# Will this change to a Trainium2 kernel pass its check?

The kernel runs 3 model parts in a row (bertl, olmo1, exaone) on the 8 cores of one Trainium2 chip. It is written with Tile and Bass and kept as a source tree under src/, which a build step joins into one file. The check builds it, runs it in the instruction-level simulator with the race detector on, and compares the outputs with a reference. The source before the change passes.

## The change

~~~diff
--- a/src/bertl/close.py
+++ b/src/bertl/close.py
@@ -1,21 +1,24 @@
 from src.bertl.config import EPS, VECTORS, group, pieces
 from src.common import rows, shares, vectors
-from src.common.order import after, end
-def run(k, name):
-    nc, t, g = k.nc, k.t, group(name)
-    ve, pe = k.ve[3], k.pe[3]
-    bank, sbank = (k.bank[i] for i in ((0, 1) if name == "A" else (3, 4)))
-    z, y0, tmp = (t[f"b_{n}{name}"] for n in ("z", "y0", "st"))
-    got = [t[f"b_g{p}"] for p in pieces(name)]
+from src.common.order import end
+BANKS = {"A": (0, 1), "B": (3, 4)}
+def add(k, name):
+    nc, t, g, pe = k.nc, k.t, group(name), k.pe[3]
+    bank, got = k.bank[BANKS[name][0]], [t[f"b_g{p}"] for p in pieces(name)]
     with k.section(f"b_close{name}") as ends:
         nc.tensor.matmul(bank[:, 0 : g.width], t["ident"][:], t[f"b_x1{name}"][:], start=True, stop=False, skip_group_check=True)
         vectors.add(k, bank, t[f"b_vec{name}"][:, VECTORS.index("b_down"), :], g.parts, g.width)
         pe.up(shares.add(k, bank, g.tok, range(g.parts), g.width, got, begun=True)[1])
-        after(nc.vector, pe)
+        end(ends, pe, bank, *got, t["ident"], t["sel16"], t[f"b_x1{name}"], t[f"b_vec{name}"], t[f"sel{g.parts}"])
+def norm(k, name):
+    t, g, ve = k.t, group(name), k.ve[3]
+    bank, sbank = (k.bank[i] for i in BANKS[name])
+    z, y0, tmp = (t[f"b_{n}{name}"] for n in ("z", "y0", "st"))
+    with k.section(f"b_norm_m{name}") as ends:
         rowz = bank[:, 0 : g.width]
         mean, rstd = rows.stats(k, rowz, g, tmp[:], sbank, EPS)
         rows.apply(k, y0[:], rowz, mean, rstd, t[f"b_g_m{name}"][:], t[f"b_b_m{name}"][:], z[:])
         end(ends, ve, z, y0, tmp, bank, sbank, t[f"b_g_m{name}"], t[f"b_b_m{name}"], t["eps5"])
-        end(ends, pe, *got, t["ident"], t["sel16"], t[g.mean], t[f"b_x1{name}"], t[f"b_vec{name}"], t[f"sel{g.parts}"])
+        end(ends, k.pe[3], t[g.mean])
         end(ends, k.po[2], t["half"])
 
--- a/src/bertl/ffn.py
+++ b/src/bertl/ffn.py
@@ -1,29 +1,31 @@
-from src.bertl.config import group, pieces
+from src.bertl.config import group
 from src.common import shares
 from src.common.base import ACT, P
 from src.common.order import end
-def up(k, name):
+def up(k, name, half):
     nc, t, g = k.nc, k.t, group(name)
     made, done = k.pe[0], k.ac[0]
-    hid, xg, n, blocks = t[f"b_hid{name}"], t[f"b_xg{name}"], 8 * g.tok, g.width // P
-    tiles = [(q * blocks + b, b * P + q * g.tok) for b in range(blocks) for q in range(g.parts)]
-    with k.section(f"b_up{name}") as ends:
+    hid, xg, blocks = t[f"b_hid{name}"], t[f"b_xg{name}{half}"], g.width // P
+    tiles = [(q * blocks + b, (b * g.parts + q) * 32) for b in range(blocks) for q in range(g.parts)]
+    with k.section(f"b_up{name}{half}") as ends:
         for j in range(4):
+            bank = k.bank[j][:, 0:256]
             for i, (kt, at) in enumerate(tiles):
-                ins = nc.tensor.matmul(k.bank[j][:, 0:n], t["b_wup"][:, kt, j::4], xg[:, :, at : at + g.tok], start=i == 0, stop=i == len(tiles) - 1)
+                ins = nc.tensor.matmul(bank, t["b_wup"][:, kt, j::4], xg[:, :, at : at + 32], start=i == 0, stop=i == len(tiles) - 1)
                 if not i and not j:
                     k.pe[1].up(ins)
             made.up(ins)
             nc.scalar.wait_ge(made.sem, j + 1)
-            done.up(nc.scalar.activation(shares.by_piece(hid[:, j, :], g.tok // 16), shares.by_core(k.bank[j][:, 0:n], g.tok // 16), ACT.Gelu_apprx_tanh, bias=t["b_bup"][:, j : j + 1], scale=1.0))
+            done.up(nc.scalar.activation(shares.by_piece(hid[:, j, 256 * half : 256 * half + 256], 2), shares.by_core(bank, 2), ACT.Gelu_apprx_tanh, bias=t["b_bup"][:, j : j + 1], scale=1.0))
         end(ends, done, hid, t["b_bup"], *k.bank[0:4])
         end(ends, made, xg, t["b_wup"])
 def down(k, name, lo, hi):
-    t, g, jobs = k.t, group(name), []
+    t, jobs = k.t, []
     hid = t[f"b_hid{name}"]
-    for h, p in list(enumerate(pieces(name)))[lo:hi]:
+    for n in range(lo, hi):
+        h, c = n // 2, n % 2 * 512
         xs = [hid[:, j, h * P : h * P + P] for j in range(4)]
-        jobs += [(t[f"b_s{p}"], slice(c, c + 512), xs, [t["b_wdn"][:, j, c : c + 512] for j in range(4)]) for c in (0, 512)]
+        jobs.append((t[f"b_s{name}{h}"], slice(c, c + 512), xs, [t["b_wdn"][:, j, c : c + 512] for j in range(4)]))
     banks = [k.bank[i] for i in ((4, 5, 6, 7) if name == "A" else (3, 4, 7))]
     shares.make(k, f"b_down{name}{lo}", jobs, (t["b_wdn"], hid), banks, by_act=name == "B")
 
--- a/src/bertl/out.py
+++ b/src/bertl/out.py
@@ -40,9 +40,10 @@
         end(ends, k.po[2], t["half"])
 def flip(k, name, g):
     t, ve = k.t, k.ve[3]
-    flips, out = [k.bank[i] for i in BANKS[name][2:]], t[f"b_x1t{name}"]
+    flips, outs = [k.bank[i] for i in BANKS[name][2:]], [t[f"b_x1t{name}{h}"] for h in range(g.tok // 32)]
     with k.section(f"b_flip{name}") as ends:
-        rows.flip(k, out, t[f"b_x1{name}"][:], flips, g.width)
-        end(ends, ve, out, *flips)
+        for out, at in zip(outs, rows.flip(k, outs, t[f"b_x1{name}"][:], flips, g.width)):
+            end(ends, ve, out, at=at)
+        end(ends, ve, *flips)
         end(ends, k.pe[3], t[f"b_x1{name}"], t["ident"])
 
--- a/src/bertl/plan.py
+++ b/src/bertl/plan.py
@@ -29,9 +29,8 @@
             (f"b_st{n}", 98 * KB + (0 if a else 64), (P, 12), F32, "b_out", "o_out"),
             (f"b_y0{n}", 204 * KB + (0 if a else 1024), (P, g.width), BF, "b_close", "o_out"),
         ]
-    for n, at, to in (("A", 94 * KB + 512, 51), ("B", 95 * KB + 512, 59)):
-        width = 512 if n == "A" else 256
-        rows += [(f"b_x1t{n}", at, (P, width), BF, "b_out", "b_up"), (f"b_xg{n}", to * KB, (P, 8, width), BF, "b_out", "b_down")]
+    for i, n in enumerate(("A0", "A1", "B0")):
+        rows += [(f"b_x1t{n}", 94 * KB + 512 * (i + 1), (P, 256), BF, "b_out", "b_up"), (f"b_xg{n}", (51 + 4 * i) * KB, (P, 8, 256), BF, "b_out", "b_down")]
     for i, n in enumerate((*pieces("A"), *pieces("B"))):
         rows += [(f"b_{x}{n}", (at + 2 * i) * KB, (P, 1024), BF, "b_attend", last) for x, at, last in (("s", 69, "o_enter"), ("g", 81, "o_out" if n in pieces("B") else "b_close"))]
     return rows
--- a/src/common/rows.py
+++ b/src/common/rows.py
@@ -38,7 +38,7 @@
         ve.up(nc.vector.tensor_scalar(out, scratch, rstd, None, ALU.mult))
     else:
         ve.up(nc.vector.scalar_tensor_tensor(out, scratch, rstd, bias, ALU.mult, ALU.add))
-def flip(k, out, src, banks, width, step=1):
+def flip(k, outs, src, banks, width, step=1):
     nc, t, ve, pe = k.nc, k.t, k.ve[3], k.pe[3]
     n = width // len(banks)
     after(nc.tensor, ve)
@@ -49,7 +49,14 @@
             block = src[:, b::step] if step > 1 else src[:, b * 128 : b * 128 + 128]
             ins = nc.tensor.transpose(to[:, j * 128 : j * 128 + 128], block, t["ident"][:])
         pe.up(ins)
-    for i, bank in enumerate(banks):
-        nc.vector.wait_ge(pe.sem, pe.n - len(banks) + 1 + i)
-        ve.up(nc.vector.tensor_copy(out[:, i * n : i * n + n], bank[:].bitcast(src.dtype)[:, 0:n]))
+    made = []
+    for j, out in enumerate(outs):
+        for i, bank in enumerate(banks):
+            if not j:
+                nc.vector.wait_ge(pe.sem, pe.n - len(banks) + 1 + i)
+            have = bank[:].bitcast(src.dtype)[:, 0:n].rearrange("p (x h i) -> p h x i", h=len(outs), i=32)[:, j]
+            m = n // len(outs)
+            ve.up(nc.vector.tensor_copy(out[:, i * m : i * m + m].rearrange("p (x i) -> p x i", i=32), have))
+        made.append(ve.n)
+    return made
 
--- a/src/olmo1/attend.py
+++ b/src/olmo1/attend.py
@@ -79,7 +79,7 @@
         soft.expo(1)
         nc.scalar.wait_ge(mixed.sem, 2)
         kept.up(nc.scalar.copy(t["o_r"][:], ro))
-        end(ends, made, t["o_ng"], *(t[f"o_raw{n}"] for n in "qkv"), t["swap"], bank[3])
+        end(ends, made, t["o_ng0"], t["o_ng1"], *(t[f"o_raw{n}"] for n in "qkv"), t["swap"], bank[3])
         end(ends, mixed, t["o_qk0"], t["o_qk1"], t["o_v"], t["o_p"], t["o_pT"], t["o_inv"], t["ident"], t["causal"])
         end(ends, soft.exped, *bank[0:2], t["o_sm"])
         end(ends, soft.copied, bank[4])
@@ -94,7 +94,7 @@
         for v in range(2):
             ins = qkv.values(k, 1, v, k.bank[7])
         made.up(ins)
-        end(ends, made, t["o_ng"], *(t[f"o_raw{n}"] for n in "qkv"), k.bank[5], k.bank[7])
+        end(ends, made, t["o_ng1"], *(t[f"o_raw{n}"] for n in "qkv"), k.bank[5], k.bank[7])
 def second(k):
     nc, t, bank = k.nc, k.t, k.bank
     made, raw, turned = k.pe[3], k.ac[3], k.ve[4]
--- a/src/olmo1/enter.py
+++ b/src/olmo1/enter.py
@@ -15,8 +15,10 @@
 def flip(k):
     t, ve = k.t, k.ve[3]
     with k.section("o_enter_flip") as ends:
-        rows.flip(k, t["o_nt"], t["o_n0"][:], [k.bank[5], k.bank[6]], 512, step=4)
-        end(ends, ve, t["o_nt"], k.bank[5], k.bank[6])
+        outs = [t["o_nt0"], t["o_nt1"]]
+        for out, at in zip(outs, rows.flip(k, outs, t["o_n0"][:], [k.bank[5], k.bank[6]], 512, step=4)):
+            end(ends, ve, out, at=at)
+        end(ends, ve, k.bank[5], k.bank[6])
         end(ends, k.pe[3], t["ident"], t["o_n0"])
 def residual(k):
     nc, t = k.nc, k.t
--- a/src/olmo1/out.py
+++ b/src/olmo1/out.py
@@ -1,7 +1,7 @@
 from src.common import rows, shares, vectors
 from src.common.order import after, end
 from src.olmo1.config import EPS, G
-BANKS = {"A": (0, 1, 2, 5), "B": (6, 4, 7, 5)}
+BANKS = {"A": (0, 1, 2, 4), "B": (6, 4, 7, 5)}
 def project(k, name):
     t, jobs, mix = k.t, [], k.t[f"o_mixT{'AB'.index(name)}"]
     for h in range(2):
@@ -36,7 +36,7 @@
     t, ve = k.t, k.ve[3]
     flips, out = [k.bank[i] for i in BANKS[name][2:]], t[f"o_ht{name}"]
     with k.section(f"o_flip{name}") as ends:
-        rows.flip(k, out, t[f"o_h2{name}"][:], flips, 512, step=4)
+        rows.flip(k, [out], t[f"o_h2{name}"][:], flips, 512, step=4)
         end(ends, ve, out, *flips)
         end(ends, k.pe[3], t[f"o_h2{name}"], t["ident"])
 
--- a/src/olmo1/plan.py
+++ b/src/olmo1/plan.py
@@ -6,8 +6,8 @@
     rows += [(f"o_cs{i}", (9 + i) * KB, (P, 4, P), BF, "start", "o_enter") for i in range(2)]
     rows += [("vec_a", 11 * KB, (P, 4, 4), BF, "start", "b_flip"), ("cols", 205 * KB + 512, (P, 16), F32, "b_flip", "b_down")]
     rows += [("o_cst", 194 * KB, (P, 2, 512), BF, "o_enter", "o_qkv")]
-    rows += [("o_n0", 96 * KB, (P, 512), BF, "b_close", "o_enter"), ("o_nt", 97 * KB, (P, 512), BF, "b_close", "o_enter")]
-    rows += [("o_ng", 175 * KB, (P, 8, 512), BF, "o_enter", "o_qkv")]
+    rows += [("o_n0", 96 * KB, (P, 512), BF, "b_close", "o_enter"), *((f"o_nt{i}", 97 * KB + 512 * i, (P, 256), BF, "b_close", "o_enter") for i in range(2))]
+    rows += [(f"o_ng{i}", (175 + 4 * i) * KB, (P, 8, 256), BF, "o_enter", "o_qkv") for i in range(2)]
     rows += [("o_rope", 77 * KB, (P, 4, 2, 256), BF, "o_qkv", "o_attend")]
     rows += [(f"o_qk{h}", (188 + 2 * h) * KB, (P, 2, 512), BF, "o_qkv", "o_attend") for h in range(2)]
     rows += [("o_v", 192 * KB, (P, 4, 256), BF, "o_qkv", "o_attend")]
--- a/src/olmo1/qkv.py
+++ b/src/olmo1/qkv.py
@@ -1,16 +1,16 @@
 from src.common.base import ACT, ALU, P
 from src.olmo1.config import SCALE
-TILES = [(4 * q + b, b * 128 + q * 64) for b in range(4) for q in range(2)]
+TILES = [(4 * q + b, b * 64 + q * 32) for b in range(4) for q in range(2)]
 def project(k, g, h, bank):
     for i, n in enumerate("qk"):
         for j, (kt, at) in enumerate(TILES):
-            w, x = k.t[f"o_raw{n}"][:, kt, 128 * h : 128 * h + 128], k.t["o_ng"][:, :, at + 32 * g : at + 32 * g + 32]
+            w, x = k.t[f"o_raw{n}"][:, kt, 128 * h : 128 * h + 128], k.t[f"o_ng{g}"][:, :, at : at + 32]
             ins = k.nc.tensor.matmul(bank[:, 256 * i : 256 * i + 256], w, x, start=not i and not j, stop=j == 7, skip_group_check=True)
     return ins
 def values(k, g, v, bank):
     for j, (kt, at) in enumerate(TILES):
         for r in range(4):
-            x = k.t["o_ng"][:, 4 * v + r, at + 32 * g : at + 32 * g + 32]
+            x = k.t[f"o_ng{g}"][:, 4 * v + r, at : at + 32]
             to = bank[32 * r : 32 * r + 32, v * 256 : v * 256 + 256]
             ins = k.nc.tensor.matmul(to, x, k.t["o_rawv"][:, kt, :], start=not v and not j, stop=j == 7, skip_group_check=True)
     return ins
--- a/src/schedule.py
+++ b/src/schedule.py
@@ -35,7 +35,7 @@
     bridge(k, 7, 14)
     b_flip.run(k)
     out, got = ({n: [t[f"b_{x}{p}"] for p in pieces(n)] for n in "AB"} for x in "sg")
-    with meeting(k, [*got["A"], *got["B"], t["b_xgA"], t["b_xgB"]], sems=4) as m:
+    with meeting(k, [*got["A"], *got["B"], *(t[f"b_xg{c}"] for c in ("A0", "A1", "B0"))], sems=5) as m:
         b_attend.run(k)
         b_out.project(k, "A")
         scatter(m, 0, got["A"], out["A"])
@@ -44,93 +44,100 @@
         o_tables.columns(k)
         b_out.spread(k, ("g_a", "b_a"))
         b_out.residual(k)
-        e_loads.past(k, "k", 0, 2, gate=(k.pe[0], 1))
         bridge(k, 5, 8)
         b_out.add(k, "A")
         b_out.norm(k, "A", A)
         b_out.add(k, "B")
         b_out.flip(k, "A", A)
-        gather(m, 2, t["b_xgA"][:], t["b_x1tA"][:])
+        for i in range(2):
+            gather(m, 2 + i, t[f"b_xgA{i}"][:], t[f"b_x1tA{i}"][:])
         b_out.norm(k, "B", B)
         b_out.flip(k, "B", B)
-        gather(m, 3, t["b_xgB"][:], t["b_x1tB"][:])
+        gather(m, 4, t["b_xgB0"][:], t["b_x1tB0"][:])
     b_out.spread(k, ("g_m", "b_m"))
     o_fold.run(k, "q")
     bridge(k, 3, 6)
     o_loads.projections(k, "kv", gate=(k.pe[1], 1))
-    e_loads.past(k, "k", 2, 3)
-    with meeting(k, [*got["A"], *got["B"], t["o_ng"]], sems=4) as m:
-        b_ffn.up(k, "A")
-        for i in (0, 2):
-            b_ffn.down(k, "A", i, i + 2)
-            scatter(m, i // 2, got["A"][i : i + 2], out["A"][i : i + 2])
-        b_ffn.up(k, "B")
-        o_fold.run(k, "k")
+    e_loads.past(k, "k", 0, 3)
+    with meeting(k, [*got["A"], t["o_ng0"], t["o_ng1"]], sems=4) as m:
+        b_ffn.up(k, "A", 0)
+        b_ffn.up(k, "A", 1)
+        for i in range(2):
+            b_ffn.down(k, "A", 4 * i, 4 * i + 4)
+            scatter(m, i, got["A"][2 * i : 2 * i + 2], out["A"][2 * i : 2 * i + 2])
+        b_ffn.up(k, "B", 0)
         o_loads.output(k, gate=(k.pe[3], 1))
-        e_loads.past(k, "k", 3, 4)
-        b_close.run(k, "A")
+        o_loads.hidden(k, "g", (0,))
+        b_close.add(k, "A")
         b_ffn.down(k, "B", 0, 1)
+        b_close.norm(k, "A")
+        b_ffn.down(k, "B", 1, 3)
         o_enter.norm(k)
-        b_ffn.down(k, "B", 1, 2)
+        b_ffn.down(k, "B", 3, 4)
         o_enter.flip(k)
-        gather(m, 3, t["o_ng"][:], t["o_nt"][:])
-        scatter(m, 2, got["B"], out["B"])
+        for i in range(2):
+            gather(m, 2 + i, t[f"o_ng{i}"][:], t[f"o_nt{i}"][:])
+    o_fold.run(k, "k")
     o_fold.run(k, "v")
     o_tables.run(k)
     o_enter.residual(k)
-    bridge(k, 7, 24)
+    bridge(k, 7, 16)
 def olmo1(k):
     t = k.t
     o_loads.gain(k)
-    o_loads.hidden(k, "g", range(6), gate=(k.pe[3], 1))
+    o_loads.hidden(k, "g", range(1, 8), gate=(k.pe[3], 1))
     out, got = ({n: [t[f"o_{x}{n}{h}"] for h in range(2)] for n in "AB"} for x in "sg")
     late = {i: o_attend.Late(k, i) for i in (2, 3)}
-    with meeting(k, [*got["A"], *got["B"], t["o_hgA"]], sems=3) as m:
+    share, late_share = ([t[f"b_{x}{p}"] for p in pieces("B")] for x in "sg")
+    with meeting(k, [*got["A"], *got["B"], t["o_hgA"], *late_share], sems=4) as m:
+        scatter(m, 3, late_share, share)
         o_attend.first(k)
         o_out.project(k, "A")
         scatter(m, 0, got["A"], out["A"])
         o_attend.rest(k)
-        e_keys.run(k, 0, 2)
-        o_attend.second(k)
-        e_keys.run(k, 2, 4)
-        late[2].score()
         o_out.spread(k)
-        o_loads.hidden(k, "g", (6, 7), gate=(k.pe[1], 1))
+        e_keys.run(k, 0, 4)
+        e_loads.past(k, "k", 3, 4, gate=(k.pe[1], 1))
         o_out.add(k, "A")
         o_out.norm(k, "A")
         o_out.flip(k, "A")
         gather(m, 2, t["o_hgA"][:], t["o_htA"][:])
-        late[2].turn()
-        b_close.run(k, "B")
-        e_keys.run(k, 4, 6)
-        late[2].mix()
-        e_keys.run(k, 6, 8)
-        late[3].score()
+        o_attend.second(k)
+        e_keys.run(k, 4, 8, by_act=True)
         o_loads.hidden(k, "u", range(8), gate=(k.pe[0], 1))
         o_loads.down(k, 2, 8)
         o_ffn.gates(k, 0, 1)
+        b_close.add(k, "B")
+        b_close.norm(k, "B")
+        late[2].score()
+        o_ffn.gates(k, 1, 3)
+        late[2].turn()
+        late[3].score()
+        o_ffn.gates(k, 3, 4)
+        late[2].mix()
         late[3].turn()
-        o_ffn.gates(k, 1, 2)
+        o_ffn.gates(k, 4, 5)
         late[3].mix()
-        o_ffn.gates(k, 2, 3)
+        o_ffn.gates(k, 5, 6)
         o_out.project(k, "B")
         scatter(m, 1, got["B"], out["B"])
     y0 = {n: k.nc.dram_tensor(f"y0{n}", [8, 128, g.width], BF) for n, g in GROUPS}
-    o_ffn.gates(k, 3, 7)
+    o_ffn.gates(k, 6, 8)
     e_attend.clear(k)
+    o_ffn.ups(k, 0, 3)
     o_out.add(k, "B")
     o_loads.down(k, 0, 2)
     e_loads.queries(k)
     e_loads.past(k, "v", 0, 4)
     with meeting(k, [t["o_hgB"], *y0.values()]) as m:
-        o_ffn.gates(k, 7, 8)
+        o_ffn.ups(k, 3, 4)
         o_out.norm(k, "B")
-        o_ffn.ups(k, 0, 2)
+        o_ffn.ups(k, 4, 6)
         o_out.flip(k, "B")
         gather(m, 0, t["o_hgB"][:], t["o_htB"][:])
         for i, n in enumerate("AB"):
             gather(m, 1 + i, y0[n][:, :, :], t[f"b_y0{n}"][:])
-        o_ffn.ups(k, 2, 8)
+        o_ffn.ups(k, 6, 8)
     store_y0(k, y0)
 def shares_of(k, name):
     return ([[k.t[f"o_d{x}{name}{h}{i}"] for h in range(2)] for i in range(3)] for x in "sg")
@@ -182,30 +189,31 @@
     e_out.add_norm(k, "a", True)
     o_ffn.gate_up(k, "B", 13, 14)
     e_out.flip(k)
-    o_ffn.gate_up(k, "B", 14, 15)
+    o_ffn.gate_up(k, "B", 14, 16)
     e_ffn.run(k)
-    o_ffn.gate_up(k, "B", 15, 16)
     send, recv = shares_of(k, "B")
     with meeting(k, [*sum(recv, []), t["e_parts1"], t["o_allA"], *(t[f"o_allB{i}"] for i in range(3))], sems=8) as m:
+        o_ffn.down(k, "B", 0)
+        scatter(m, 0, recv[0], send[0])
+        send_rows(k, m, 4)
+        store_rows(k, "A")
+        o_ffn.down(k, "B", 1)
+        scatter(m, 1, recv[1], send[1])
         e_out.partial(k, "m", [f"e_wd{i}" for i in range(4)], "e_hid")
         gather_rows(m, 3, t["e_parts1"][:], t["e_part"][:])
-        send_rows(k, m, 4)
-        store_rows(k, "A")
-        o_ffn.down(k, "B", 0)
-        scatter(m, 0, recv[0], send[0])
-        e_out.total(k, "m", "e_parts1")
-        o_ffn.down(k, "B", 1)
-        scatter(m, 1, recv[1], send[1])
-        e_out.add_norm(k, "m", False)
         o_close.run(k, "B", (0,))
+        send_rows(k, m, 5, 0)
+        store_rows(k, "B", 0)
         o_ffn.down(k, "B", 2)
         scatter(m, 2, recv[2], send[2])
+        o_close.run(k, "B", (1,))
+        send_rows(k, m, 6, 1)
+        store_rows(k, "B", 1)
+        e_out.total(k, "m", "e_parts1")
+        e_out.add_norm(k, "m", False)
+        o_close.run(k, "B", (2,))
+        send_rows(k, m, 7, 2)
         for q in range(4):
             k.stores.put(k.outs[2][:, q * 512 : q * 512 + 512], t["e_xb"][32 * q : 32 * q + 16, :])
-        send_rows(k, m, 5, 0)
-        store_rows(k, "B", 0)
-        for i in (1, 2):
-            o_close.run(k, "B", (i,))
-            send_rows(k, m, 5 + i, i)
-            store_rows(k, "B", i)
+        store_rows(k, "B", 2)
 
~~~

## Review

The diff moves b_x1tA, b_x1tB and b_xgA, b_xgB into three pieces and re-places the calls in src/schedule.py. Which tiles does src/bertl/plan.py place near 51, 59, 94 and 95 KB, and between which sections does each tile live?

~~~text
$ cat -n src/bertl/plan.py | sed -n '1,40p'
1	from src.bertl.config import GROUPS, SPREAD, pieces
2	from src.common.arena import KB
3	from src.common.base import BF, F32, P
4	def table():
5	    rows = [(f"b_x{i}", (99 + 2 * i) * KB, (P, 1024), BF, "start", "b_flip") for i in range(6)]
6	    rows += [(f"b_xt{b}", (111 + 6 * b) * KB, (P, 8, 384), BF, "b_flip", "b_attend") for b in range(2)]
7	    rows += [(f"b_w{n}", (123 + 2 * i) * KB, (P, 8, P), BF, "start", "b_attend") for i, n in enumerate("qkv")]
8	    for b in range(2):
9	        rows += [(f"b_{n}t{b}", 129 * KB + 768 * (2 * i + b), (P, 384), BF, "b_qkv", "b_attend") for i, n in enumerate("qk")]
10	        rows += [(f"b_v{b}", 132 * KB + 768 * b, (P, 3, P), BF, "b_qkv", "b_attend")]
11	        rows += [(f"b_r{b}", 145 * KB + 512 + 768 * b, (P, 384), BF, "b_attend", "b_attend")]
12	        rows += [(f"b_pT{b}", 136 * KB + 512 + 4608 * b, (P, 2, 3, 384), BF, "b_attend", "b_attend")]
13	    rows += [("b_p", 133 * KB + 512, (P, 2, 2, 384), BF, "b_attend", "b_attend"), ("b_sm", 192 * KB + 512, (P, 2, 4), F32, "b_attend", "b_attend"), ("b_inv", 192 * KB + 544, (P, 6, 2), BF, "b_attend", "b_attend")]
14	    rows += [("b_wo", 147 * KB, (P, 1024), BF, "start", "b_out")]
15	    for i, n in enumerate(SPREAD):
16	        rows += [(f"b_{n}A", (183 + i) * KB, (P, 512), BF, "b_attend", "b_close"), (f"b_{n}B", 15 * KB + 512 * i, (P, 256), BF, "b_attend", "o_out")]
17	    rows += [("b_vecA", 3 * KB, (2, 6, 512), BF, "start", "b_close"), ("b_vecB", 12 * KB, (4, 6, 256), BF, "start", "o_out")]
18	    rows += [("b_xo", 189 * KB, (96, 1024), BF, "start", "b_out")]
19	    rows += [(f"b_b{n}", 192 * KB + 32 * i, (P, 4 if n == "up" else 1), F32, "start", "b_down") for i, n in enumerate(("q", "k", "up"))]
20	    rows += [("b_bv", 192 * KB + 256, (P, P), BF, "start", "b_attend")]
21	    rows += [("b_mixT", 199 * KB + 512, (P, 6, P), BF, "b_attend", "b_out")]
22	    rows += [("b_wup", 35 * KB, (P, 8, 512), BF, "start", "b_down"), ("b_wdn", 43 * KB, (P, 4, 1024), BF, "start", "o_enter")]
23	    for n, g in GROUPS:
24	        a = n == "A"
25	        rows += [
26	            (f"b_z{n}", (195 if a else 17) * KB, (P, g.width), F32, "b_out", "b_close" if a else "o_out"),
27	            (f"b_hid{n}", (63 if a else 67) * KB, (P, 4, 8 * g.tok), BF, "b_up", "b_down" if a else "o_enter"),
28	            (f"b_x1{n}", 93 * KB + (0 if a else 1024), (P, g.width), BF, "b_out", "o_out"),
29	            (f"b_st{n}", 98 * KB + (0 if a else 64), (P, 12), F32, "b_out", "o_out"),
30	            (f"b_y0{n}", 204 * KB + (0 if a else 1024), (P, g.width), BF, "b_close", "o_out"),
31	        ]
32	    for n, at, to in (("A", 94 * KB + 512, 51), ("B", 95 * KB + 512, 59)):
33	        width = 512 if n == "A" else 256
34	        rows += [(f"b_x1t{n}", at, (P, width), BF, "b_out", "b_up"), (f"b_xg{n}", to * KB, (P, 8, width), BF, "b_out", "b_down")]
35	    for i, n in enumerate((*pieces("A"), *pieces("B"))):
36	        rows += [(f"b_{x}{n}", (at + 2 * i) * KB, (P, 1024), BF, "b_attend", last) for x, at, last in (("s", 69, "o_enter"), ("g", 81, "o_out" if n in pieces("B") else "b_close"))]
37	    return rows
~~~

The old rows place b_xgA at 51 KB, b_xgB at 59 KB, and the b_s shares of group B after those of A from 69 KB, with last phase o_enter. The diff now scatters those B shares inside olmo1 of src/schedule.py. How does that file order its phases, meetings and bridges?

~~~text
$ cat -n src/schedule.py | sed -n '1,80p'
1	from src.bertl import attend as b_attend, close as b_close, ffn as b_ffn, flip as b_flip, loads as b_loads, out as b_out
2	from src.bertl import plan as b_plan
3	from src.bertl.config import A, B, GROUPS, pieces
4	from src.common import consts
5	from src.common.base import BF
6	from src.common.exchange import gather, gather_rows, meeting, scatter
7	from src.common.first import Stores
8	from src.common.warm import bridge
9	from src.exaone import attend as e_attend, ffn as e_ffn, keys as e_keys, loads as e_loads, out as e_out
10	from src.exaone import plan as e_plan, qkv as e_qkv
11	from src.olmo1 import attend as o_attend, close as o_close, enter as o_enter, ffn as o_ffn, fold as o_fold, loads as o_loads, out as o_out
12	from src.olmo1 import plan as o_plan, qkv as o_qkv, tables as o_tables
13	from src.olmo1.config import PARTS
14	LIFE = ["start", "b_flip", "b_qkv", "b_attend", "b_out", "b_up", "b_down", "b_close", "o_enter", "o_qkv", "o_attend", "o_out", "e_keys"]
15	LIFE += ["o_ffnA", "o_closeA", "e_qkv", "e_attend", "e_flip", "e_mix", "e_out", "e_norm", "e_ffn", "e_close", "o_upB", "o_downB", "o_closeB", "end"]
16	def place(k, arena):
17	    for table in (consts.table("start", "end"), b_plan.table(), o_plan.table(), e_plan.table()):
18	        arena.place(table, LIFE)
19	def run(k):
20	    bertl(k)
21	    olmo1(k)
22	    group_b(k)
23	def bertl(k):
24	    t = k.t
25	    b_loads.first(k)
26	    k.stores = Stores(k)
27	    consts.make(k.nc, t)
28	    b_loads.vectors(k)
29	    o_loads.first(k)
30	    e_loads.first(k)
31	    e_qkv.tables(k)
32	    b_loads.hidden(k, gate=(k.pe[2], 3))
33	    b_loads.own(k)
34	    o_loads.projections(k, "q")
35	    bridge(k, 7, 14)
36	    b_flip.run(k)
37	    out, got = ({n: [t[f"b_{x}{p}"] for p in pieces(n)] for n in "AB"} for x in "sg")
38	    with meeting(k, [*got["A"], *got["B"], t["b_xgA"], t["b_xgB"]], sems=4) as m:
39	        b_attend.run(k)
40	        b_out.project(k, "A")
41	        scatter(m, 0, got["A"], out["A"])
42	        b_out.project(k, "B")
43	        scatter(m, 1, got["B"], out["B"])
44	        o_tables.columns(k)
45	        b_out.spread(k, ("g_a", "b_a"))
46	        b_out.residual(k)
47	        e_loads.past(k, "k", 0, 2, gate=(k.pe[0], 1))
48	        bridge(k, 5, 8)
49	        b_out.add(k, "A")
50	        b_out.norm(k, "A", A)
51	        b_out.add(k, "B")
52	        b_out.flip(k, "A", A)
53	        gather(m, 2, t["b_xgA"][:], t["b_x1tA"][:])
54	        b_out.norm(k, "B", B)
55	        b_out.flip(k, "B", B)
56	        gather(m, 3, t["b_xgB"][:], t["b_x1tB"][:])
57	    b_out.spread(k, ("g_m", "b_m"))
58	    o_fold.run(k, "q")
59	    bridge(k, 3, 6)
60	    o_loads.projections(k, "kv", gate=(k.pe[1], 1))
61	    e_loads.past(k, "k", 2, 3)
62	    with meeting(k, [*got["A"], *got["B"], t["o_ng"]], sems=4) as m:
63	        b_ffn.up(k, "A")
64	        for i in (0, 2):
65	            b_ffn.down(k, "A", i, i + 2)
66	            scatter(m, i // 2, got["A"][i : i + 2], out["A"][i : i + 2])
67	        b_ffn.up(k, "B")
68	        o_fold.run(k, "k")
69	        o_loads.output(k, gate=(k.pe[3], 1))
70	        e_loads.past(k, "k", 3, 4)
71	        b_close.run(k, "A")
72	        b_ffn.down(k, "B", 0, 1)
73	        o_enter.norm(k)
74	        b_ffn.down(k, "B", 1, 2)
75	        o_enter.flip(k)
76	        gather(m, 3, t["o_ng"][:], t["o_nt"][:])
77	        scatter(m, 2, got["B"], out["B"])
78	    o_fold.run(k, "v")
79	    o_tables.run(k)
80	    o_enter.residual(k)
~~~

The B shares concern bytes as well: the diff shows o_rope at 77 KB from o_qkv on. Which definitions in src/common place tiles by phase, open sections and order a tile's next reader?

~~~text
$ grep -rnE '^def |^class |^    def |PHASES|tile_critical|release|free' src/common
src/common/first.py:1:class Stores:
src/common/first.py:2:    def __init__(self, k):
src/common/first.py:4:    def put(self, out, src):
src/common/warm.py:3:def fill(k, bank, n):
src/common/warm.py:9:def bridge(k, bank, n):
src/common/arena.py:4:class Arena:
src/common/arena.py:5:    def __init__(self, k, stack):
src/common/arena.py:10:    def place(self, table, life):
src/common/arena.py:19:def _product(shape):
src/common/shares.py:2:def by_core(x, n):
src/common/shares.py:4:def by_piece(x, n):
src/common/shares.py:6:def make(k, name, jobs, tensors, banks, by_act=False):
src/common/shares.py:7:    nc, freed = k.nc, []
src/common/shares.py:13:                nc.tensor.wait_ge(*freed[n - len(banks)])
src/common/shares.py:19:            freed.append((by.sem, by.up(copy(out[:, cols], bank[:]))))
src/common/shares.py:22:def add(k, bank, tok, parts, width, pieces, begun, at=0):
src/common/stream.py:4:def slices(dst, src):
src/common/stream.py:13:class Stream:
src/common/stream.py:14:    def __init__(self, k):
src/common/stream.py:17:    def feed(self, name, loads, queue=None, gate=None):
src/common/stream.py:22:            with self.k.tc.tile_critical(name=f"{name}{i}", done=done):
src/common/stream.py:32:def by_four(w):
src/common/order.py:2:class Count:
src/common/order.py:3:    def __init__(self, tc, name):
src/common/order.py:5:    def up(self, ins, by=1):
src/common/order.py:9:class Kit:
src/common/order.py:10:    def __init__(self, tc, ins, outs):
src/common/order.py:17:    def section(self, name):
src/common/order.py:21:        with self.tc.tile_critical(name=name, done=done):
src/common/order.py:28:def end(ends, count, *tensors, at=None):
src/common/order.py:30:def after(engine, count):
src/common/rows.py:6:class Group:
src/common/rows.py:11:    def mean(self):
src/common/rows.py:13:def stats(k, z, g, tmp, bank, eps):
src/common/rows.py:32:def apply(k, out, z, mean, rstd, gain, bias, scratch):
src/common/rows.py:41:def flip(k, out, src, banks, width, step=1):
src/common/consts.py:19:def table(first, last):
src/common/consts.py:21:def make(nc, t):
src/common/consts.py:22:    def fill(name, value):
src/common/consts.py:24:    def bands(name, steps, value):
(58 lines in all)
~~~

LIFE in src/schedule.py lines 14-15 orders phases by name: o_enter comes before o_qkv. The grep named Arena.place at src/common/arena.py line 10 and the section code in order.py. How does place decide which slots overlap, and does it use only LIFE or the order of accesses?

~~~text
$ cat -n src/common/arena.py | sed -n '1,30p'
1	from src.common.base import BF, F32, P
2	KB = 1024
3	SIZE = 207 * KB
4	class Arena:
5	    def __init__(self, k, stack):
6	        self.k, nc = k, k.nc
7	        stack.enter_context(nc.sbuf_tensor("arena", [P, SIZE // 4], F32))
8	        self.base, self.placed = nc.sbuf_base - SIZE, []
9	        k.bank = [nc.alloc_psum_tensor(f"bank{i}", [P, 512], F32) for i in range(8)]
10	    def place(self, table, life):
11	        for name, at, shape, dtype, first, last in table:
12	            size = (2 if dtype == BF else 4) * _product(shape[1:])
13	            a, b = life.index(first), life.index(last)
14	            assert at % 32 == 0 and at + size <= SIZE and a <= b, name
15	            for other, lo, hi, c, d in self.placed:
16	                assert at >= hi or at + size <= lo or a > d or b < c, f"{name} meets {other}"
17	            self.placed.append((name, at, at + size, a, b))
18	            self.k.t[name] = self.k.nc.alloc_sbuf_tensor_at(name, list(shape), dtype, offset=self.base + at)
19	def _product(shape):
20	    n = 1
21	    for s in shape:
22	        n *= s
23	    return n
~~~

Which lines of src mention o_rope, b_s shares, o_ng and the piece names?

~~~text
$ grep -rnE 'o_rope|b_ng|o_ng|o_nt|b_s\{|\(f?"[a-z_{}A-Za-z0-9]+", \(?(69|7[0-9]|8[0-9]|9[0-9]) ?[*+]|def pieces|e_k[a-z]*\{?' src
src/olmo1/plan.py:9:    rows += [("o_n0", 96 * KB, (P, 512), BF, "b_close", "o_enter"), ("o_nt", 97 * KB, (P, 512), BF, "b_close", "o_enter")]
src/olmo1/plan.py:10:    rows += [("o_ng", 175 * KB, (P, 8, 512), BF, "o_enter", "o_qkv")]
src/olmo1/plan.py:11:    rows += [("o_rope", 77 * KB, (P, 4, 2, 256), BF, "o_qkv", "o_attend")]
src/olmo1/plan.py:24:    rows += [(f"o_wd{j}", (99 + 4 * j) * KB, (P, 2048), BF, "o_ffnA", "o_downB") for j in range(8)]
src/olmo1/plan.py:26:    rows += [("o_u", 196 * KB, (P, 512), F32, "o_out", "e_keys")]
src/olmo1/plan.py:35:            (f"o_hg{n}", (184 if i else 167) * KB, (P, 8, 512), BF, "e_keys" if i else "o_out", "o_upB" if i else "o_ffnA"),
src/olmo1/plan.py:40:        rows += [(f"o_allB{i}", (59 + 8 * i) * KB, (P, 8, 512), BF, "o_downB", "end"), (f"o_y1B{i}", (83 + i) * KB, (P, 512), BF, "o_downB", "end")]
src/olmo1/enter.py:18:        rows.flip(k, t["o_nt"], t["o_n0"][:], [k.bank[5], k.bank[6]], 512, step=4)
src/olmo1/enter.py:19:        end(ends, ve, t["o_nt"], k.bank[5], k.bank[6])
src/olmo1/attend.py:82:        end(ends, made, t["o_ng"], *(t[f"o_raw{n}"] for n in "qkv"), t["swap"], bank[3])
src/olmo1/attend.py:88:        end(ends, turned, t["o_rope"], t["o_cst"])
src/olmo1/attend.py:97:        end(ends, made, t["o_ng"], *(t[f"o_raw{n}"] for n in "qkv"), k.bank[5], k.bank[7])
src/olmo1/attend.py:114:        end(ends, turned, t["o_rope"], t["o_cst"], t["o_qk0"], t["o_qk1"], bank[3], bank[5])
src/olmo1/qkv.py:7:            w, x = k.t[f"o_raw{n}"][:, kt, 128 * h : 128 * h + 128], k.t["o_ng"][:, :, at + 32 * g : at + 32 * g + 32]
src/olmo1/qkv.py:13:            x = k.t["o_ng"][:, 4 * v + r, at + 32 * g : at + 32 * g + 32]
src/olmo1/qkv.py:19:        count.up(k.nc.scalar.activation(k.t["o_rope"][:, ring, i, :], bank[:, 256 * i : 256 * i + 256], ACT.Copy, scale=scale))
src/olmo1/qkv.py:21:    return k.nc.tensor.matmul(bank[:], k.t["swap"][:], k.t["o_rope"][:, ring, :, :].rearrange("p n c -> p (n c)"), start=True, stop=True)
src/olmo1/qkv.py:25:    a, b = t["o_rope"][:, 2, :, :], t["o_rope"][:, 3, :, :]
src/olmo1/qkv.py:26:    count.up(nc.vector.tensor_tensor(a, t["o_rope"][:, ring, :, :], cos, ALU.mult))
src/main.py:15:def tile_stack_bertl_olmo1_exaone_kernel(tc, ins, outs):
src/bertl/config.py:10:def pieces(name):
src/bertl/plan.py:5:    rows = [(f"b_x{i}", (99 + 2 * i) * KB, (P, 1024), BF, "start", "b_flip") for i in range(6)]
src/bertl/plan.py:28:            (f"b_x1{n}", 93 * KB + (0 if a else 1024), (P, g.width), BF, "b_out", "o_out"),
src/bertl/plan.py:29:            (f"b_st{n}", 98 * KB + (0 if a else 64), (P, 12), F32, "b_out", "o_out"),
src/bertl/plan.py:32:    for n, at, to in (("A", 94 * KB + 512, 51), ("B", 95 * KB + 512, 59)):
src/bertl/ffn.py:26:        jobs += [(t[f"b_s{p}"], slice(c, c + 512), xs, [t["b_wdn"][:, j, c : c + 512] for j in range(4)]) for c in (0, 512)]
src/bertl/out.py:19:        jobs += [(t[f"b_s{p}"], slice(c, c + 512), [x], [t["b_wo"][:, c : c + 512]]) for c in (0, 512)]
src/schedule.py:9:from src.exaone import attend as e_attend, ffn as e_ffn, keys as e_keys, loads as e_loads, out as e_out
src/schedule.py:14:LIFE = ["start", "b_flip", "b_qkv", "b_attend", "b_out", "b_up", "b_down", "b_close", "o_enter", "o_qkv", "o_attend", "o_out", "e_keys"]
src/schedule.py:62:    with meeting(k, [*got["A"], *got["B"], t["o_ng"]], sems=4) as m:
src/schedule.py:76:        gather(m, 3, t["o_ng"][:], t["o_nt"][:])
src/schedule.py:93:        e_keys.run(k, 0, 2)
src/schedule.py:95:        e_keys.run(k, 2, 4)
src/schedule.py:105:        e_keys.run(k, 4, 6)
src/schedule.py:107:        e_keys.run(k, 6, 8)
src/exaone/plan.py:5:    rows += [(f"e_kp{i}", (19 + 4 * i) * KB, (P, 4, 8, 64), BF, "b_up", "e_keys") for i in range(4)]
src/exaone/plan.py:6:    rows += [(f"e_kT{i}", (3 + 4 * i) * KB, (P, 4, 512), BF, "e_keys", "e_attend") for i in range(4)]
src/exaone/plan.py:17:    rows += [("e_kn", 201 * KB + 928, (P, 16), BF, "e_attend", "e_attend"), ("e_rs", 201 * KB + 960, (P, 2), F32, "e_qkv", "e_qkv")]
src/exaone/attend.py:17:        ve.up(nc.vector.tensor_copy(t["e_kn"][:], banks[0][:, 64 : 64 + B]))
src/exaone/attend.py:19:        end(ends, ve, t["e_kn"], t["e_qb"], k.bank[5])
(48 lines in all)
~~~

Arena.place compares byte ranges and positions in LIFE, not the accesses. The o_rope row spans 77 to 81 KB (4 x 2 x 256 x 2 bytes) and b_s pieces number 4 and 5 of line 36 would lie at 77 and 79 KB. What do all lines of src/common/exchange.py do with sources, semaphores and completion in meeting, scatter and gather?

~~~text
$ grep -rnE . src/common/exchange.py
1:from contextlib import contextmanager
2:from src.common.base import GROUP
3:@contextmanager
4:def meeting(k, recvs, stream=None, sems=None):
5:    with k.tc.collective(replica_groups=GROUP, shared_outs=[r[:] for r in recvs], sems=sems or len(recvs), stream=stream) as cc:
6:        yield cc
7:def scatter(cc, i, recvs, sends):
8:    n = 0
9:    for recv, send in zip(recvs, sends):
10:        n += cc.remote_dma_broadcast_einops(recv[:], send[:], remote_sem=cc.sems[i], rearrange="R (S i) f -> S (R i) f", sizes={"i": 16})
11:    cc.wait_inc(cc.sems[i], n, acquire=[recv[:] for recv in recvs])
12:def gather(cc, i, recv, send):
13:    to = "S p R f" if recv.shape[1] == 8 else "S R p f"
14:    n = cc.remote_dma_broadcast_einops(recv, send, remote_sem=cc.sems[i], repeat="R p f -> " + to)
15:    cc.wait_inc(cc.sems[i], n, acquire=[recv])
16:def gather_rows(cc, i, recv, send):
17:    n = 0
18:    for q in range(4):
19:        n += cc.remote_dma_broadcast_einops(recv[:, q, :], send[32 * q : 32 * q + 16, :], remote_sem=cc.sems[i], repeat="R i f -> S (R i) f")
20:    cc.wait_inc(cc.sems[i], n, acquire=[recv])
~~~

The 77 KB bytes have a second side: src/olmo1/attend.py and qkv.py write o_rope. On which bank and with which waits does first write it, and what do rest and second hold?

~~~text
$ cat -n src/olmo1/attend.py | sed -n '58,118p'
58	        for h in range(2):
59	            nc.vector.wait_ge(raw.sem, 3 + 2 * h)
60	            if h:
61	                after(nc.vector, turned)
62	            qkv.turn(k, 0, h, bank[h], h, turned, (made.sem, 3 + h))
63	        soft.best(0)
64	        soft.best(1)
65	        for u in range(2):
66	            soft.inverse(u)
67	            copy(k, soft, u, u)
68	        nc.vector.wait_ge(kept.sem, 1)
69	        nc.vector.wait_ge(mixed.sem, 3)
70	        scale(k, 0, po, scaled)
71	        raw.up(nc.scalar.activation(t["junk"][:], t["half"][:], ACT.Exp))
72	        end(ends, raw, t["junk"], t["half"])
73	        for h in range(2):
74	            nc.scalar.wait_ge(made.sem, 1 + h)
75	            qkv.keep(k, bank[h], h, raw)
76	        nc.scalar.wait_ge(made.sem, 5)
77	        raw.up(nc.scalar.copy(t["o_v"][:, 0:2, :], bank[2][:].rearrange("p (t c) -> p t c", t=2)))
78	        soft.expo(0)
79	        soft.expo(1)
80	        nc.scalar.wait_ge(mixed.sem, 2)
81	        kept.up(nc.scalar.copy(t["o_r"][:], ro))
82	        end(ends, made, t["o_ng"], *(t[f"o_raw{n}"] for n in "qkv"), t["swap"], bank[3])
83	        end(ends, mixed, t["o_qk0"], t["o_qk1"], t["o_v"], t["o_p"], t["o_pT"], t["o_inv"], t["ident"], t["causal"])
84	        end(ends, soft.exped, *bank[0:2], t["o_sm"])
85	        end(ends, soft.copied, bank[4])
86	        end(ends, soft.recip, t["o_sm"])
87	        end(ends, kept, bank[2])
88	        end(ends, turned, t["o_rope"], t["o_cst"])
89	        end(ends, scaled, t["o_mixT0"], t["o_r"], bank[6])
90	def rest(k):
91	    t, made = k.t, k.pe[3]
92	    with k.section("o_rest") as ends:
93	        made.up(qkv.project(k, 1, 1, k.bank[5]))
94	        for v in range(2):
95	            ins = qkv.values(k, 1, v, k.bank[7])
96	        made.up(ins)
97	        end(ends, made, t["o_ng"], *(t[f"o_raw{n}"] for n in "qkv"), k.bank[5], k.bank[7])
98	def second(k):
99	    nc, t, bank = k.nc, k.t, k.bank
100	    made, raw, turned = k.pe[3], k.ac[3], k.ve[4]
101	    with k.section("o_second") as ends:
102	        for h in range(2):
103	            qkv.keep(k, bank[3 + 2 * h], h, raw)
104	            after(nc.tensor, raw)
105	            made.up(qkv.swap(k, bank[3 + 2 * h], h))
106	        raw.up(nc.scalar.copy(t["o_v"][:, 2:4, :], bank[7][:].rearrange("p (t c) -> p t c", t=2)))
107	        for h in range(2):
108	            nc.vector.wait_ge(raw.sem, 2 + 2 * h)
109	            if h:
110	                after(nc.vector, turned)
111	            qkv.turn(k, 1, h, bank[3 + 2 * h], h, turned, (made.sem, 1 + h))
112	        end(ends, made, t["swap"])
113	        end(ends, raw, t["o_v"], bank[7])
114	        end(ends, turned, t["o_rope"], t["o_cst"], t["o_qk0"], t["o_qk1"], bank[3], bank[5])
115	class Late:
116	    def __init__(self, k, i):
117	        self.k, self.i = k, i
118	        self.a, self.b, self.to = ((3, 5, 4), (3, 5, 7))[i - 2]
~~~

The diff writes order through end with at= and section. How do Count, Kit.section, end and after in src/common/order.py turn these into done marks for tile_critical?

~~~text
$ grep -rnE . src/common/order.py
1:from contextlib import contextmanager
2:class Count:
3:    def __init__(self, tc, name):
4:        self.sem, self.n, self.past = tc.alloc_semaphore(name), 0, 0
5:    def up(self, ins, by=1):
6:        ins.then_inc(self.sem, by)
7:        self.n += by
8:        return self.n
9:class Kit:
10:    def __init__(self, tc, ins, outs):
11:        self.tc, self.nc, self.ins, self.outs = tc, tc.nc, ins, outs
12:        for name, n in (("pe", 4), ("ac", 4), ("ve", 5), ("po", 3)):
13:            setattr(self, name, [Count(tc, f"{name}{i}") for i in range(n)])
14:        self.counts = [*self.pe, *self.ac, *self.ve, *self.po]
15:        self.t = {}
16:    @contextmanager
17:    def section(self, name):
18:        for c in self.counts:
19:            c.past, c.n = c.past + c.n, 0
20:        ends, done = [], {}
21:        with self.tc.tile_critical(name=name, done=done):
22:            yield ends
23:            for c in self.counts:
24:                if c.n:
25:                    done[c.sem, c.n] = []
26:            for c, n, tensors in ends:
27:                done.setdefault((c.sem, n), []).extend(x[:] for x in tensors)
28:def end(ends, count, *tensors, at=None):
29:    ends.append((count, count.n if at is None else at, tensors))
30:def after(engine, count):
31:    engine.wait_ge(count.sem, count.n)
~~~

exchange.py passes sources straight to the remote copy, so the 77 KB hazard is open until the library is read. A second one: e_kT2 and e_kT3 lie at 11 to 19 KB (exaone plan line 6), over b_vecB at 12 KB, b_*B at 15 KB and b_zB at 17 KB, and e_keys.run(k, 4, 8) now precedes b_close.add B. Which e_kT does each step of src/exaone/keys.py write?

~~~text
$ grep -rnE . src/exaone/keys.py
1:from src.common.base import BF, P
2:from src.common.order import end
3:def run(k, lo, hi, by_act=False):
4:    nc, t = k.nc, k.t
5:    flipped, by_ve, by_ac, freed = k.pe[0], k.ve[0], k.ac[0], {}
6:    banks = [k.bank[i] for i in (1, 2, 4, 0)]
7:    with k.section(f"e_keys{lo}") as ends:
8:        for u in range(lo, hi):
9:            bank = banks[u % 4][:].bitcast(BF)
10:            if u >= lo + 4:
11:                nc.tensor.wait_ge(*freed[u - 4])
12:            for i in range(8):
13:                src = t[f"e_kp{u // 2}"][:, 2 * (u % 2) + i // 4, 2 * (i % 4) : 2 * (i % 4) + 2, :].rearrange("p c e -> p (c e)")
14:                ins = nc.tensor.transpose(bank[:, i * P : (i + 1) * P], src, t["ident"][:])
15:            made = flipped.up(ins)
16:            out = t[f"e_kT{u // 2}"][:, 2 * (u % 2) : 2 * (u % 2) + 2, :].rearrange("p b s -> p (b s)")
17:            engine, copy, by = (nc.scalar, nc.scalar.copy, by_ac) if by_act or u % 2 else (nc.vector, nc.vector.tensor_copy, by_ve)
18:            engine.wait_ge(flipped.sem, made)
19:            freed[u] = by.sem, by.up(copy(out, bank))
20:            end(ends, by, t[f"e_kT{u // 2}"], banks[u % 4])
21:            end(ends, flipped, t[f"e_kp{u // 2}"])
22:        end(ends, flipped, t["ident"])
~~~

keys.py line 16 answers it: steps 4 and 5 write e_kT2 (11 to 15 KB), steps 6 and 7 e_kT3 (15 to 19 KB). b_vecB (12 to 15 KB) is read by b_close.add B only after e_keys.run(k, 4, 8) in the new order. Which library lines report a read of bytes that another tensor has since written?

~~~text
$ grep -rnE '(another|other|different|newer) (tensor|tile)|[Oo]verwritten|[Uu]nwritten|[Ss]tale|[Uu]ninit|[Cc]lobber|last.writer' lib/concourse
(library or docs, not printed)
~~~

That pattern named check_uninitialized_reads at lib/concourse/timeline_sim.py line 176. The kind of failure is open. Do the docs say how overlapping allocations from alloc_sbuf_tensor_at are ordered?

~~~text
$ grep -rnE 'alloc_sbuf_tensor_at|overlap.*(tensor|tile|alloc|address|byte)|uninitiali[sz]ed|same (bytes|memory|address)|another tensor|alias|shared_outs|(bytes|memory).*(owner|owned|written by)' docs
(library or docs, not printed)
~~~

docs/trainium-docs/programming-models/02-tile.md line 154 says that tensors which alloc_sbuf_tensor_at placed on shared bytes under different names are aliases, and that outside a section's body and at its edges Tile orders accesses to them as it orders overlapping accesses to one tensor. The keys and the close are separate sections, so the overwrite is likely ordered, not racing. b_zB (F32, 17 to 18 KB) is also placed over e_kT3. Does rows.apply or stats write F32 scratch there, and which lines read e_kT and b_vec?

~~~text
$ grep -rnE 'scratch|e_kT|b_vec|b_z\{|def (stats|apply)|ve\.up\(nc\.vector|vectors\.(add|spread)|b_g_m|finite|e_p\b|e_sc' src
src/olmo1/tables.py:6:        ve.up(nc.vector.tensor_copy(t["cols"][:], t["vec_a"][:].rearrange("p q b -> p (q b)")))
src/olmo1/tables.py:21:        ve.up(nc.vector.tensor_copy(cst[64:128, 1, :], bank[64:128, 512:1024]))
src/olmo1/close.py:19:        ve.up(nc.vector.tensor_tensor(target(k, name, parts[0])[rows, :], bank[rows, :], t[f"o_x1{name}"][rows, :], ALU.add))
src/olmo1/enter.py:11:        ve.up(nc.vector.tensor_scalar(n0[:], y[:], mean, rstd, ALU.subtract, ALU.mult))
src/olmo1/out.py:20:    vectors.spread(k, "o_spread", [(k.t["o_gm"], k.t["o_vec"], k.t["o_vec"][:], G.parts)], (7,))
src/bertl/flip.py:22:                by_ve.up(nc.vector.tensor_copy(target(k, i), src))
src/bertl/close.py:12:        vectors.add(k, bank, t[f"b_vec{name}"][:, VECTORS.index("b_down"), :], g.parts, g.width)
src/bertl/close.py:17:        rows.apply(k, y0[:], rowz, mean, rstd, t[f"b_g_m{name}"][:], t[f"b_b_m{name}"][:], z[:])
src/bertl/close.py:18:        end(ends, ve, z, y0, tmp, bank, sbank, t[f"b_g_m{name}"], t[f"b_b_m{name}"], t["eps5"])
src/bertl/close.py:19:        end(ends, pe, *got, t["ident"], t["sel16"], t[g.mean], t[f"b_x1{name}"], t[f"b_vec{name}"], t[f"sel{g.parts}"])
src/bertl/plan.py:17:    rows += [("b_vecA", 3 * KB, (2, 6, 512), BF, "start", "b_close"), ("b_vecB", 12 * KB, (4, 6, 256), BF, "start", "o_out")]
src/bertl/plan.py:26:            (f"b_z{n}", (195 if a else 17) * KB, (P, g.width), F32, "b_out", "b_close" if a else "o_out"),
src/bertl/loads.py:26:            k.nc.gpsimd.dma_start(out=k.t[f"b_vec{n}"][:, i, :], in_=k.ins[f"bertl_{v}"][:].rearrange("(q c) -> q c", q=g.parts))
src/bertl/attend.py:83:            out_ve.up(nc.vector.tensor_scalar(t[f"b_qt{b}"][:], bank[6 if b else 5][:, 0:384], t["b_bq"][:], 0.125, ALU.add, ALU.mult))
src/bertl/attend.py:86:            out_ve.up(nc.vector.tensor_tensor(t[f"b_v{b}"][:], bank[6 if b else 7][:, 0:384].rearrange("p (i c) -> p i c", i=3), t["b_bv"][:].unsqueeze(1).to_broadcast([P, 3, P]), ALU.add))
src/bertl/out.py:12:            made.up(vectors.add(k, bank, t[f"b_vec{name}"][:, VECTORS.index("b_o"), :], g.parts, g.width))
src/bertl/out.py:13:            end(ends, made, bank, t[f"b_vec{name}"], t[f"sel{g.parts}"])
src/bertl/out.py:28:    jobs = [(k.t[f"b_{v}{n}"], k.t[f"b_vec{n}"], k.t[f"b_vec{n}"][:, VECTORS.index(v), :], g.parts) for v in names for n, g in GROUPS]
src/bertl/out.py:29:    vectors.spread(k, "b_spread" + names[0], jobs, (4, 5))
src/common/rows.py:13:def stats(k, z, g, tmp, bank, eps):
src/common/rows.py:16:    ve.up(nc.vector.bn_stats(st, z))
src/common/rows.py:18:    ve.up(nc.vector.bn_aggr(mv, st))
src/common/rows.py:20:    ve.up(nc.vector.scalar_tensor_tensor(mv[:, 1:2], mv[:, 0:1], mv[:, 0:1], mv[:, 1:2], ALU.mult, ALU.add))
src/common/rows.py:24:    ve.up(nc.vector.tensor_tensor(m, bank[:, 0:2], t[eps][:], ALU.add))
src/common/rows.py:26:    ve.up(nc.vector.tensor_tensor(sq, m[:, 0:1], m[:, 0:1], ALU.mult))
src/common/rows.py:28:    ve.up(nc.vector.tensor_scalar(r, m[:, 1:2], sq, EPS[eps], ALU.subtract, ALU.max))
src/common/rows.py:32:def apply(k, out, z, mean, rstd, gain, bias, scratch):
src/common/rows.py:34:    ve.up(nc.vector.scalar_tensor_tensor(scratch, z, mean, gain, ALU.subtract, ALU.mult))
src/common/rows.py:38:        ve.up(nc.vector.tensor_scalar(out, scratch, rstd, None, ALU.mult))
src/common/rows.py:40:        ve.up(nc.vector.scalar_tensor_tensor(out, scratch, rstd, bias, ALU.mult, ALU.add))
src/common/rows.py:54:        ve.up(nc.vector.tensor_copy(out[:, i * n : i * n + n], bank[:].bitcast(src.dtype)[:, 0:n]))
src/exaone/plan.py:6:    rows += [(f"e_kT{i}", (3 + 4 * i) * KB, (P, 4, 512), BF, "e_keys", "e_attend") for i in range(4)]
src/exaone/plan.py:20:    rows += [("e_pn", 203 * KB + 704, (16, P), BF, "e_flip", "e_mix"), *((f"e_p{i}", (204 - 39 * i) * KB, (P, 4, P), BF, "e_attend", "e_flip") for i in range(2))]
src/exaone/ffn.py:19:        ve.up(nc.vector.tensor_tensor(t["e_hid"][:, :, 0:B], banks["u"][:, 0:64].rearrange("p (j i) -> p j i", i=B), t["e_sg"][:], ALU.mult))
src/exaone/attend.py:17:        ve.up(nc.vector.tensor_copy(t["e_kn"][:], banks[0][:, 64 : 64 + B]))
src/exaone/attend.py:30:    with k.section("e_scores") as ends:
src/exaone/attend.py:37:                    nc.tensor.matmul(both[par][quad(c), :], qb[e, 4 * c + i, :], t[f"e_kT{c}"][e, i, :], start=i == 0, stop=i == 3)
src/exaone/attend.py:44:        ve.up(nc.vector.tensor_reduce(best, both[0][:], X, ALU.max, negate=True))
src/exaone/attend.py:45:        ve.up(nc.vector.tensor_reduce(other, both[1][:], X, ALU.max, negate=True))
src/exaone/attend.py:47:        ve.up(nc.vector.tensor_scalar(tmp, last[:, 0:1], -1.0, best, ALU.mult, ALU.min))
(69 lines in all)
~~~

The grep shows that rows.apply writes the scratch (rows.py line 34), which close.py passes as F32 b_zB at 17 to 18 KB, and src/exaone/attend.py line 37 later reads e_kT3 from 15 to 19 KB. The earlier overwrite is decisive: e_kT2 covers b_vecB before it is read. How does the check report this?

## Verdict

1. In olmo1 the change runs e_keys.run(k, 4, 8) before b_close.add B and norm B. Before, b_close.run B stood after key steps 0 to 3 and ahead of steps 4 to 7.
2. keys.py line 19 writes e_kT{u // 2}. By exaone plan line 6, e_kT2 lies at 3 + 8 = 11 to 15 KB and e_kT3 at 15 to 19 KB.
3. b_vecB lies at 12 to 15 KB (bertl plan line 17), the spread B vectors start at 15 KB (line 16), b_zB at 17 KB (line 26), each until o_out. close.py reads b_vecB, b_g_mB and b_b_mB, now after the keys replaced their bytes. The old order ran the close first.
4. Arena.place compares LIFE names, where o_out precedes e_keys, so its assertion does not see the new call order. By 02-tile.md line 154 accesses to such aliases are ordered at the edges of sections; the keys come first in the new call order, so the close likely reads after them. A race is unlikely.
5. norm B then writes F32 scratch over part of e_kT3, read at exaone/attend.py line 37. Wrong or non-finite values would follow if the first read is not reported.
6. o_rope (77 to 81 KB) over the late B shares: the alias rule likely orders it; the collective's release of its sources was not read, so this is open. The new banks, the gathers and the semaphore numbers of the meetings are also open.
7. The replaced b_vecB bytes weigh most: a read of SBUF that is now another tensor's.

Forecast: bad read.

## The check

~~~text
tile_stack_bertl_olmo1_exaone.py: 41 modules, 1795 lines
E   concourse.bass_interp.WorkerFailure: Worker process crashed during simulation: 1 (exit code 1), 2 (exit code 1), 3 (exit code 1), 4 (exit code 1), 5 (exit code 1), 6 (exit code 1), 7 (exit code 1), 8 (exit code 1)
E   Worker 1 raised RuntimeError: Attempt to read data for sbuf tensor timed_kernel/b_x1B_158 (id: 71) accessed memory that's potentially conflicting with
E     - timed_kernel/o_wu6_228 (debug: Some(OpDebugInfo(OpDebugInfoData { op_name: None, tensorizer_id: None, filename: Some("tile_stack_bertl_olmo1_exaone.py"), lineno: Some(32), bass_funcname: Some("common_arena__Arena.place"), kernel_name: Some("test_tile_stack_bertl_olmo1_exaone:timed_kernel"), 
E    [len(self.mem_ids) = 258]
E   caused by RuntimeError: in instruction I-2415: OpDebugInfo(OpDebugInfoData { op_name: None, tensorizer_id: None, filename: Some("tile_stack_bertl_olmo1_exaone.py"), lineno: Some(573), bass_funcname: Some("bertl_close__add"), kernel_name: Some("test_tile_stack_bertl_olmo1_exaone:timed_kernel"), 
E   (The other workers' errors are in this exception's `raised`, and on stderr.)
1 failed
~~~

## Finding the cause

The run stopped in bertl_close add on a read of b_x1B whose bytes were last written through o_wu6, a tile that the key hazard did not include. Where does the olmo1 plan place o_wu, o_wd, o_wg and the tiles of ffn, and which of them meet 12 to 20 KB or 89 to 99 KB?

~~~text
$ cat -n src/olmo1/plan.py | sed -n '1,45p'
1	from src.common.arena import KB
2	from src.common.base import BF, F32, P
3	def table():
4	    rows = [(f"o_raw{n}", at * KB, (P, 16, 256), BF, first, "o_qkv") for n, at, first in (("q", 155, "start"), ("k", 139, "b_up"), ("v", 147, "b_up"))]
5	    rows += [("o_fold", 163 * KB, (P, 4, 256), F32, "b_out", "b_down")]
6	    rows += [(f"o_cs{i}", (9 + i) * KB, (P, 4, P), BF, "start", "o_enter") for i in range(2)]
7	    rows += [("vec_a", 11 * KB, (P, 4, 4), BF, "start", "b_flip"), ("cols", 205 * KB + 512, (P, 16), F32, "b_flip", "b_down")]
8	    rows += [("o_cst", 194 * KB, (P, 2, 512), BF, "o_enter", "o_qkv")]
9	    rows += [("o_n0", 96 * KB, (P, 512), BF, "b_close", "o_enter"), *((f"o_nt{i}", 97 * KB + 512 * i, (P, 256), BF, "b_close", "o_enter") for i in range(2))]
10	    rows += [(f"o_ng{i}", (175 + 4 * i) * KB, (P, 8, 256), BF, "o_enter", "o_qkv") for i in range(2)]
11	    rows += [("o_rope", 77 * KB, (P, 4, 2, 256), BF, "o_qkv", "o_attend")]
12	    rows += [(f"o_qk{h}", (188 + 2 * h) * KB, (P, 2, 512), BF, "o_qkv", "o_attend") for h in range(2)]
13	    rows += [("o_v", 192 * KB, (P, 4, 256), BF, "o_qkv", "o_attend")]
14	    rows += [("o_p", 184 * KB, (P, 2, 2, 512), BF, "o_attend", "o_attend"), ("o_pT", 163 * KB, (P, 2, 2, 512), BF, "o_attend", "o_attend")]
15	    rows += [(f"o_mixT{i}", (198 + i) * KB, (P, 2, 256), BF, "o_attend", "o_out") for i in range(2)]
16	    rows += [("o_r", 201 * KB, (P, 2, 256), BF, "o_attend", "o_attend")]
17	    rows += [("o_sm", 205 * KB + 704, (P, 2, 4), F32, "o_attend", "o_attend"), ("o_inv", 205 * KB + 736, (P, 2, 2), BF, "o_attend", "o_attend")]
18	    rows += [("o_st0", 205 * KB + 768, (P, 12), F32, "b_close", "o_enter")]
19	    rows += [("o_wo", 131 * KB, (P, 2, 2048), BF, "b_out", "o_out")]
20	    for n, x, at in (("A", "s", (123, 127)), ("A", "g", (107, 111)), ("B", "s", (147, 151)), ("B", "g", (99, 103))):
21	        rows += [(f"o_{x}{n}{h}", at[h] * KB, (P, 2048), BF, "o_attend", "o_out") for h in range(2)]
22	    rows += [(f"o_wg{i}", (35 + 4 * i) * KB, (P, 2, 1024), BF, "o_qkv", "o_upB") for i in range(8)]
23	    rows += [(f"o_wu{i}", (67 + 4 * i) * KB, (P, 2, 1024), BF, "o_ffnA", "o_upB") for i in range(8)]
24	    rows += [(f"o_wd{j}", (99 + 4 * j) * KB, (P, 2048), BF, "o_ffnA", "o_downB") for j in range(8)]
25	    rows += [("o_gm", 183 * KB, (P, 512), BF, "o_attend", "o_out"), ("o_vec", 200 * KB, (4, 512), BF, "o_qkv", "o_out"), ("o_hid", 131 * KB, (P, 8, 256), BF, "o_ffnA", "o_downB")]
26	    rows += [("o_u", 196 * KB, (P, 512), F32, "o_out", "e_keys")]
27	    rows += [("o_sgA", 163 * KB, (P, 8, 256), BF, "o_ffnA", "o_ffnA")]
28	    rows += [("o_sg", 163 * KB, (P, 2, 256), BF, "o_closeA", "o_upB")]
29	    for i, n in enumerate("AB"):
30	        rows += [
31	            (f"o_yd{n}", (202 + i) * KB, (P, 512), BF, "o_enter", "o_out"),
32	            (f"o_x1{n}", (175 + 2 * i) * KB, (P, 512), F32, "o_out", "o_close" + n),
33	            (f"o_h2{n}", (179 + i) * KB, (P, 512), BF, "o_out", "o_ffnA"),
34	            (f"o_ht{n}", (181 + i) * KB, (P, 512), BF, "o_out", "o_ffnA"),
35	            (f"o_hg{n}", (184 if i else 167) * KB, (P, 8, 512), BF, "e_keys" if i else "o_out", "o_upB" if i else "o_ffnA"),
36	            (f"o_st{n}", 205 * KB + 832 + 64 * i, (P, 12), F32, "o_out", "o_out"),
37	        ]
38	    rows += [("o_y1A", 164 * KB, (P, 512), BF, "o_closeA", "end"), ("o_allA", 51 * KB, (P, 8, 512), BF, "o_downB", "end")]
39	    for i in range(3):
40	        rows += [(f"o_allB{i}", (59 + 8 * i) * KB, (P, 8, 512), BF, "o_downB", "end"), (f"o_y1B{i}", (83 + i) * KB, (P, 512), BF, "o_downB", "end")]
41	        for n, first, last in (("A", "o_ffnA", "o_closeA"), ("B", "o_downB", "o_closeB")):
42	            rows += [(f"o_d{x}{n}{h}{i}", (base + 4 * h + (0, 2, 3)[i]) * KB, (P, 512 if i else 1024), BF, first, last) for x, base in (("s", 135), ("g", 143)) for h in range(2)]
43	    return rows
~~~

The o_wu6 bytes overlap b_x1B. What is the changed order in olmo1 between the loads, the keys and b_close, with their gates?

~~~text
$ cat -n src/schedule.py | sed -n '56,135p'
56	        gather(m, 4, t["b_xgB0"][:], t["b_x1tB0"][:])
57	    b_out.spread(k, ("g_m", "b_m"))
58	    o_fold.run(k, "q")
59	    bridge(k, 3, 6)
60	    o_loads.projections(k, "kv", gate=(k.pe[1], 1))
61	    e_loads.past(k, "k", 0, 3)
62	    with meeting(k, [*got["A"], t["o_ng0"], t["o_ng1"]], sems=4) as m:
63	        b_ffn.up(k, "A", 0)
64	        b_ffn.up(k, "A", 1)
65	        for i in range(2):
66	            b_ffn.down(k, "A", 4 * i, 4 * i + 4)
67	            scatter(m, i, got["A"][2 * i : 2 * i + 2], out["A"][2 * i : 2 * i + 2])
68	        b_ffn.up(k, "B", 0)
69	        o_loads.output(k, gate=(k.pe[3], 1))
70	        o_loads.hidden(k, "g", (0,))
71	        b_close.add(k, "A")
72	        b_ffn.down(k, "B", 0, 1)
73	        b_close.norm(k, "A")
74	        b_ffn.down(k, "B", 1, 3)
75	        o_enter.norm(k)
76	        b_ffn.down(k, "B", 3, 4)
77	        o_enter.flip(k)
78	        for i in range(2):
79	            gather(m, 2 + i, t[f"o_ng{i}"][:], t[f"o_nt{i}"][:])
80	    o_fold.run(k, "k")
81	    o_fold.run(k, "v")
82	    o_tables.run(k)
83	    o_enter.residual(k)
84	    bridge(k, 7, 16)
85	def olmo1(k):
86	    t = k.t
87	    o_loads.gain(k)
88	    o_loads.hidden(k, "g", range(1, 8), gate=(k.pe[3], 1))
89	    out, got = ({n: [t[f"o_{x}{n}{h}"] for h in range(2)] for n in "AB"} for x in "sg")
90	    late = {i: o_attend.Late(k, i) for i in (2, 3)}
91	    share, late_share = ([t[f"b_{x}{p}"] for p in pieces("B")] for x in "sg")
92	    with meeting(k, [*got["A"], *got["B"], t["o_hgA"], *late_share], sems=4) as m:
93	        scatter(m, 3, late_share, share)
94	        o_attend.first(k)
95	        o_out.project(k, "A")
96	        scatter(m, 0, got["A"], out["A"])
97	        o_attend.rest(k)
98	        o_out.spread(k)
99	        e_keys.run(k, 0, 4)
100	        e_loads.past(k, "k", 3, 4, gate=(k.pe[1], 1))
101	        o_out.add(k, "A")
102	        o_out.norm(k, "A")
103	        o_out.flip(k, "A")
104	        gather(m, 2, t["o_hgA"][:], t["o_htA"][:])
105	        o_attend.second(k)
106	        e_keys.run(k, 4, 8, by_act=True)
107	        o_loads.hidden(k, "u", range(8), gate=(k.pe[0], 1))
108	        o_loads.down(k, 2, 8)
109	        o_ffn.gates(k, 0, 1)
110	        b_close.add(k, "B")
111	        b_close.norm(k, "B")
112	        late[2].score()
113	        o_ffn.gates(k, 1, 3)
114	        late[2].turn()
115	        late[3].score()
116	        o_ffn.gates(k, 3, 4)
117	        late[2].mix()
118	        late[3].turn()
119	        o_ffn.gates(k, 4, 5)
120	        late[3].mix()
121	        o_ffn.gates(k, 5, 6)
122	        o_out.project(k, "B")
123	        scatter(m, 1, got["B"], out["B"])
124	    y0 = {n: k.nc.dram_tensor(f"y0{n}", [8, 128, g.width], BF) for n, g in GROUPS}
125	    o_ffn.gates(k, 6, 8)
126	    e_attend.clear(k)
127	    o_ffn.ups(k, 0, 3)
128	    o_out.add(k, "B")
129	    o_loads.down(k, 0, 2)
130	    e_loads.queries(k)
131	    e_loads.past(k, "v", 0, 4)
132	    with meeting(k, [t["o_hgB"], *y0.values()]) as m:
133	        o_ffn.ups(k, 3, 4)
134	        o_out.norm(k, "B")
135	        o_ffn.ups(k, 4, 6)
~~~

Which stream, gate and tiles do the loads hidden and down use?

~~~text
$ grep -rnE . src/olmo1/loads.py
1:from src.common.base import P
2:from src.common.stream import by_four
3:from src.olmo1.config import G
4:def first(k):
5:    t, I, load = k.t, k.ins, k.nc.gpsimd.dma_start
6:    for i, n in enumerate(("cos", "sin")):
7:        for h in range(2):
8:            load(out=t[f"o_cs{i}"][:, :, h * 64 : h * 64 + 64], in_=I[f"olmo1_{n}"][:, :].rearrange("(t p) e -> p t e", p=P))
9:    load(out=t["vec_a"][:], in_=I["olmo1_g_a"][:].rearrange("(q p b) -> p q b", q=4, b=4))
10:def projections(k, names, gate=None):
11:    k.stream.feed("o_raw", [(k.t[f"o_raw{n}"], [(k.t[f"o_raw{n}"][:].rearrange("p (q b) c -> p q (b c)", q=4), by_four(k.ins[f"olmo1_w_{n}"]))]) for n in names], gate=gate)
12:def output(k, gate=None):
13:    k.stream.feed("o_wo", [(k.t["o_wo"], [(k.t["o_wo"][:], k.ins["olmo1_w_o"][:, :].rearrange("(h p) c -> p h c", p=P))])], gate=gate)
14:def hidden(k, n, which, gate=None):
15:    src = k.ins["olmo1_w_gate" if n == "g" else "olmo1_w_up"]
16:    rows = [src[i // 2 * 512 : i // 2 * 512 + 512, :].rearrange("(p b) c -> p b c", b=4)[:, 2 * (i % 2) : 2 * (i % 2) + 2, :] for i in which]
17:    k.stream.feed(f"o_w{n}{which[0]}", [(k.t[f"o_w{n}{i}"], [(k.t[f"o_w{n}{i}"][:], x)]) for i, x in zip(which, rows)], gate=gate)
18:def gain(k):
19:    k.stream.feed("o_vec", [(k.t["o_vec"], [(k.t["o_vec"][:], k.ins["olmo1_g_m"][:].rearrange("(q c) -> q c", q=G.parts))])])
20:def down(k, lo, hi, gate=None):
21:    wd = k.ins["olmo1_w_down"]
22:    k.stream.feed(f"o_wd{lo}", [(k.t[f"o_wd{j}"], [(k.t[f"o_wd{j}"][:], wd[j * P : (j + 1) * P, :])]) for j in range(lo, hi)], gate=gate)
~~~

The gate passed to hidden reaches Stream.feed, named by an earlier grep. How does feed apply a gate?

~~~text
$ grep -rnE . src/common/stream.py
1:from src.common.base import BF
2:RING = 16
3:SLICE = 2048
4:def slices(dst, src):
5:    size = 2 if dst.dtype == BF else 4
6:    for n in dst.shape[1:]:
7:        size *= n
8:    n = min(max(1, size // SLICE), dst.shape[1])
9:    w = dst.shape[1] // n
10:    if w == 1 and len(dst.shape) > 2 and size > n * SLICE:
11:        return [x for i in range(n) for x in slices(dst[:, i], src[:, i])]
12:    return [(dst[:, i * w : i * w + w], src[:, i * w : i * w + w]) for i in range(n)]
13:class Stream:
14:    def __init__(self, k):
15:        self.k, self.i = k, 0
16:        self.sems = [k.tc.alloc_semaphore(f"load{i}") for i in range(RING)]
17:    def feed(self, name, loads, queue=None, gate=None):
18:        nc = self.k.nc
19:        queue = queue or nc.sync
20:        for i in range(0, len(loads), RING):
21:            done = {}
22:            with self.k.tc.tile_critical(name=f"{name}{i}", done=done):
23:                if gate and not i:
24:                    queue.wait_ge(gate[0].sem, gate[0].past + gate[0].n + gate[1])
25:                for tensor, parts in loads[i : i + RING]:
26:                    sem = self.sems[self.i % RING]
27:                    self.i += 1
28:                    parts = [x for dst, src in parts for x in slices(dst, src)]
29:                    for dst, src in parts:
30:                        queue.dma_start(out=dst, in_=src).then_inc(sem, 16)
31:                    done[sem, 16 * len(parts)] = [tensor[:]]
32:def by_four(w):
33:    return w[:, :].rearrange("(q p b) c -> p q (b c)", p=128, b=4)
~~~

Moving a section also moves its PSUM banks. Which banks do gates and ups of olmo1 use?

~~~text
$ grep -rnE . src/olmo1/ffn.py
1:from src.common import shares
2:from src.common.base import ACT, ALU, P
3:from src.common.order import after, end
4:from src.common.shares import by_core, by_piece
5:from src.olmo1.config import PARTS
6:TILES = [(4 * q + b, b * P + q * 32) for b in range(4) for q in range(4)]
7:def project(k, name, n, j, bank):
8:    for i, (kt, at) in enumerate(TILES):
9:        w = k.t[f"o_w{n}{kt // 2}"][:, kt % 2, j * P : (j + 1) * P]
10:        ins = k.nc.tensor.matmul(bank[:, 0:256], w, k.t[f"o_hg{name}"][:, :, at : at + 32], start=i == 0, stop=i == 15)
11:    return ins
12:def gates(k, lo, hi):
13:    nc, t = k.nc, k.t
14:    made, acted = k.pe[0], k.ac[0]
15:    with k.section(f"o_gates{lo}") as ends:
16:        for j in range(lo, hi):
17:            if j >= lo + 4:
18:                nc.tensor.wait_ge(acted.sem, j - lo - 3)
19:            made.up(project(k, "A", "g", j, k.bank[j % 4]))
20:            nc.scalar.wait_ge(made.sem, j - lo + 1)
21:            acted.up(nc.scalar.activation(t["o_sgA"][:, j, :], k.bank[j % 4][:, 0:256], ACT.Silu))
22:        end(ends, made, *(t[f"o_wg{i}"] for i in range(8)), t["o_hgA"])
23:        end(ends, acted, t["o_sgA"], *(k.bank[j % 4] for j in range(lo, min(hi, lo + 4))))
24:def ups(k, lo, hi):
25:    nc, t = k.nc, k.t
26:    made, done = k.pe[0], k.ve[0]
27:    with k.section(f"o_ups{lo}") as ends:
28:        for j in range(lo, hi):
29:            if j >= lo + 4:
30:                nc.tensor.wait_ge(done.sem, j - lo - 3)
31:            made.up(project(k, "A", "u", j, k.bank[j % 4]))
32:            nc.vector.wait_ge(made.sem, j - lo + 1)
33:            done.up(nc.vector.tensor_tensor(by_piece(t["o_hid"][:, j, :], 2), by_core(k.bank[j % 4][:, 0:256], 2), by_core(t["o_sgA"][:, j, :], 2), ALU.mult))
34:        end(ends, made, t["o_hgA"], *(t[f"o_wu{i}"] for i in range(8)))
35:        end(ends, done, t["o_sgA"], t["o_hid"], *(k.bank[j % 4] for j in range(lo, min(hi, lo + 4))))
36:def gate_up(k, name, lo, hi):
37:    nc, t = k.nc, k.t
38:    made = {"g": k.pe[0], "u": k.pe[1]}
39:    acted, done = k.ac[0], k.ve[0]
40:    hid, sg = t["o_hid"], t["o_sg"]
(74 lines in all)
~~~

The o_wu row starts at 67 KB, so o_wu6 spans 91 to 95 KB over b_x1B at 94 KB, and hidden u now precedes b_close B. A further point from olmo1/out.py line 20: spread uses bank 7 between rest, which fills it, and second, which reads it. What does the changed out.py do with banks and counts?

~~~text
$ cat -n src/olmo1/out.py | sed -n '1,45p'
1	from src.common import rows, shares, vectors
2	from src.common.order import after, end
3	from src.olmo1.config import EPS, G
4	BANKS = {"A": (0, 1, 2, 4), "B": (6, 4, 7, 5)}
5	def project(k, name):
6	    t, jobs, mix = k.t, [], k.t[f"o_mixT{'AB'.index(name)}"]
7	    for h in range(2):
8	        xs = [mix[:, i, h * 128 : h * 128 + 128] for i in range(2)]
9	        jobs += [(t[f"o_s{name}{h}"], slice(c, c + 512), xs, [t["o_wo"][:, i, c : c + 512] for i in range(2)]) for c in range(0, 2048, 512)]
10	    banks = [k.bank[i] for i in ((0, 1, 2, 4) if name == "A" else (3, 4, 5, 7))]
11	    shares.make(k, f"o_project{name}", jobs, (mix, t["o_wo"]), banks)
12	def add(k, name):
13	    nc, t, made = k.nc, k.t, k.pe[1]
14	    bank, got = k.bank[BANKS[name][0]], [t[f"o_g{name}{h}"] for h in range(2)]
15	    with k.section(f"o_add{name}") as ends:
16	        nc.tensor.matmul(bank[:], t["ident"][:], t[f"o_yd{name}"][:], start=True, stop=False, skip_group_check=True)
17	        made.up(shares.add(k, bank, G.tok, range(4), G.width, got, begun=True)[1])
18	        end(ends, made, bank, t["ident"], t["sel16"], t[f"o_yd{name}"], *got)
19	def spread(k):
20	    vectors.spread(k, "o_spread", [(k.t["o_gm"], k.t["o_vec"], k.t["o_vec"][:], G.parts)], (7,))
21	def norm(k, name):
22	    nc, t = k.nc, k.t
23	    ve, kept = k.ve[3], k.ac[3]
24	    bank, sbank = (k.bank[i] for i in BANKS[name][:2])
25	    x1, h2, tmp = (t[f"o_{n}{name}"] for n in ("x1", "h2", "st"))
26	    with k.section(f"o_norm{name}") as ends:
27	        mean, rstd = rows.stats(k, bank[:], G, tmp[:], sbank, EPS)
28	        rows.apply(k, h2[:], bank[:], mean, rstd, t["o_gm"][:], None, t["o_u"][:])
29	        after(nc.scalar, ve)
30	        kept.up(nc.scalar.copy(x1[:], bank[:]))
31	        end(ends, ve, h2, tmp, sbank, t["o_u"], t["o_gm"], t["eps6"])
32	        end(ends, kept, x1, bank)
33	        end(ends, k.pe[3], t["mean4"])
34	        end(ends, k.po[2], t["half"])
35	def flip(k, name):
36	    t, ve = k.t, k.ve[3]
37	    flips, out = [k.bank[i] for i in BANKS[name][2:]], t[f"o_ht{name}"]
38	    with k.section(f"o_flip{name}") as ends:
39	        rows.flip(k, [out], t[f"o_h2{name}"][:], flips, 512, step=4)
40	        end(ends, ve, out, *flips)
41	        end(ends, k.pe[3], t[f"o_h2{name}"], t["ident"])
~~~

out.py calls vectors.spread with bank 7. How does src/common/vectors.py write that bank and which count does it raise?

~~~text
$ grep -rnE . src/common/vectors.py
1:from src.common.order import end
2:SEL = {2: "sel2", 4: "sel4"}
3:def add(k, bank, rows, parts, width):
4:    return k.nc.tensor.matmul(bank[:, 0:width], k.t[SEL[parts]][:], rows, start=False, stop=False, skip_group_check=True)
5:def spread(k, name, jobs, banks):
6:    nc, made, done = k.nc, k.pe[2], k.ac[2]
7:    with k.section(name) as ends:
8:        for i, (dst, src, rows, parts) in enumerate(jobs):
9:            bank, width = k.bank[banks[i % len(banks)]], dst.shape[1]
10:            if i >= len(banks):
11:                nc.tensor.wait_ge(done.sem, i - len(banks) + 1)
12:            made.up(nc.tensor.matmul(bank[:, 0:width], k.t[SEL[parts]][:], rows, start=True, stop=True))
13:            nc.scalar.wait_ge(made.sem, i + 1)
14:            done.up(nc.scalar.copy(dst[:], bank[:, 0:width]))
15:            end(ends, done, dst)
16:            end(ends, made, src, k.t[SEL[parts]])
17:        end(ends, done, *(k.bank[b] for b in banks[: len(jobs)]))
~~~

The load of e_kp3 is gated on the next raise of pe[1], and e_keys(4, 8) needs that tile. Which sections of src raise pe[1] or take it as a count?

~~~text
$ grep -rnE 'pe\[1\]|pe\[2\]|k\.pe\[0:|k\.pe$|k\.pe,' src
src/olmo1/ffn.py:38:    made = {"g": k.pe[0], "u": k.pe[1]}
src/olmo1/attend.py:30:    made, mixed = k.pe[3], k.pe[2]
src/olmo1/attend.py:141:        mixed, kept, scaled = k.pe[2], k.ac[1], k.ve[3]
src/olmo1/out.py:13:    nc, t, made = k.nc, k.t, k.pe[1]
src/bertl/ffn.py:16:                    k.pe[1].up(ins)
src/schedule.py:32:    b_loads.hidden(k, gate=(k.pe[2], 3))
src/schedule.py:60:    o_loads.projections(k, "kv", gate=(k.pe[1], 1))
src/schedule.py:100:        e_loads.past(k, "k", 3, 4, gate=(k.pe[1], 1))
src/common/warm.py:11:        k.pe[2].up(fill(k, k.bank[bank], n))
src/common/warm.py:12:        end(ends, k.pe[2], k.bank[bank], k.t["zero"])
src/common/shares.py:8:    made, by_ve, by_ac = k.pe[2], k.ve[1], k.ac[1]
src/common/stream.py:8:    n = min(max(1, size // SLICE), dst.shape[1])
src/common/stream.py:9:    w = dst.shape[1] // n
src/common/vectors.py:6:    nc, made, done = k.nc, k.pe[2], k.ac[2]
src/common/vectors.py:9:            bank, width = k.bank[banks[i % len(banks)]], dst.shape[1]
src/common/exchange.py:13:    to = "S p R f" if recv.shape[1] == 8 else "S R p f"
src/common/softmax.py:6:        self.scored, self.flipped = k.pe[0:2]
src/common/softmax.py:25:            n = x.shape[1]
~~~

The vectors lines show that spread overwrites bank 7, and out.py line 17 raises pe[1] (bound to made in line 13) in o_out.add A, so the gate of e_kp3 is met before e_keys(4, 8). gates(3, 4) uses bank 3 between late[3].score and late[3].turn. Which banks and tiles does Late keep over those sections?

~~~text
$ cat -n src/olmo1/attend.py | sed -n '115,172p'
115	class Late:
116	    def __init__(self, k, i):
117	        self.k, self.i = k, i
118	        self.a, self.b, self.to = ((3, 5, 4), (3, 5, 7))[i - 2]
119	        scores = [k.bank[j][:, 0 : (i + 1) * P].unsqueeze(1) for j in (self.a, self.b)]
120	        self.soft = Softmax(k, lambda u: (i + 1) * P, lambda u: scores, [k.bank[self.to]], k.t["o_p"], k.t["o_sm"], k.t["o_inv"][:, i - 2 : i - 1, :])
121	        self.po, self.ro = (k.bank[j][:].rearrange("p (h c) -> p h c", h=2) for j in (6, 2))
122	    def score(self):
123	        k, t, soft = self.k, self.k.t, self.soft
124	        with k.section(f"o_score{self.i}") as ends:
125	            score(k, soft, 0, self.i)
126	            soft.best(0)
127	            soft.expo(0)
128	            soft.inverse(0)
129	            end(ends, soft.scored, t["o_qk0"], t["o_qk1"], t["ident"], t["causal"])
130	            end(ends, soft.exped, k.bank[self.a], k.bank[self.b], t["o_p"], t["o_sm"])
131	            end(ends, soft.recip, t["o_sm"], t["o_inv"])
132	    def turn(self):
133	        k, t, soft = self.k, self.k.t, self.soft
134	        with k.section(f"o_turn{self.i}") as ends:
135	            soft.turn(0, wait=False)
136	            copy(k, soft, 0, self.i)
137	            end(ends, soft.flipped, t["o_p"], t["ident"])
138	            end(ends, soft.copied, t["o_pT"], k.bank[self.to])
139	    def mix(self):
140	        k, t, nc = self.k, self.k.t, self.k.nc
141	        mixed, kept, scaled = k.pe[2], k.ac[1], k.ve[3]
142	        last = self.i == 3
143	        with k.section(f"o_mix{self.i}") as ends:
144	            if last:
145	                for h in range(2):
146	                    for u in range(2):
147	                        ins = nc.tensor.matmul(self.ro[:, h, u * P : (u + 1) * P], t["o_inv"][:, u, h : h + 1].to_broadcast([P, P]), t["ident"][:], start=True, stop=True, skip_group_check=True)
148	                mixed.up(ins)
149	                nc.scalar.wait_ge(mixed.sem, 1)
150	                kept.up(nc.scalar.copy(t["o_r"][:], self.ro))
151	                end(ends, kept, k.bank[2])
152	                end(ends, mixed, t["o_inv"], t["ident"])
153	            mix(k, None, 0, self.i, self.po, mixed)
154	            end(ends, mixed, t["o_v"], t["o_pT"], k.bank[6])
155	            if last:
156	                nc.vector.wait_ge(kept.sem, 1)
157	                nc.vector.wait_ge(mixed.sem, 2)
158	                scale(k, 1, self.po, scaled)
159	                end(ends, scaled, t["o_mixT1"], t["o_r"], k.bank[6])
~~~

Lines 124-130 release banks 3 and 5 inside the score section, which closes the gates(3, 4) question. o_sgA and o_pT share 163 to 167 KB, and gates now run among the late sections. Which part of o_pT do copy and mix touch for i = 2 and i = 3?

~~~text
$ cat -n src/olmo1/attend.py | sed -n '1,57p'
1	from src.common.base import ACT, ALU, P
2	from src.common.order import after, end
3	from src.common.shares import by_core, by_piece
4	from src.common.softmax import Softmax
5	from src.olmo1 import qkv
6	def score(k, soft, u, i):
7	    nc, t = k.nc, k.t
8	    lo, m = i * P, (i + 1) * P
9	    for h in range(2):
10	        to, qk = soft.head(u, h), t[f"o_qk{h}"]
11	        nc.tensor.matmul(to, qk[:, 0, lo:m], qk[:, 1, 0:m], start=True, stop=False)
12	        ins = nc.tensor.matmul(to[:, lo:m], t["ident"][:], t["causal"][:], start=False, stop=True)
13	    soft.scored.up(ins)
14	def mix(k, soft, u, i, po, count):
15	    if soft:
16	        k.nc.tensor.wait_ge(*soft.copied_at(u))
17	    for h in range(2):
18	        for j in range(i + 1):
19	            ins = k.nc.tensor.matmul(po[:, h, i % 2 * P : i % 2 * P + P], k.t["o_v"][:, j, h * P : (h + 1) * P], k.t["o_pT"][:, i % 2, h, j * P : (j + 1) * P], start=j == 0, stop=j == i, skip_group_check=True)
20	    count.up(ins)
21	def copy(k, soft, u, i):
22	    soft.copy(u, k.t["o_pT"][:, i % 2, :, 0 : (i + 1) * P].rearrange("p h (j c) -> p h j c", c=P))
23	def scale(k, g, po, count):
24	    for h in range(2):
25	        count.up(k.nc.vector.tensor_tensor(by_piece(k.t[f"o_mixT{g}"][:, h, :], 2), by_core(po[:, h, :], 2), by_core(k.t["o_r"][:, h, :], 2), ALU.mult))
26	def first(k):
27	    nc, t, bank = k.nc, k.t, k.bank
28	    scores = [bank[u][:, 0 : 256 * (u + 1)].rearrange("p (h m) -> p h m", h=2) for u in range(2)]
29	    soft = Softmax(k, lambda u: (u + 1) * P, lambda u: scores[u : u + 1], [bank[4], bank[4]], t["o_p"], t["o_sm"], t["o_inv"])
30	    made, mixed = k.pe[3], k.pe[2]
31	    raw, kept = k.ac[3], k.ac[1]
32	    turned, scaled = k.ve[4], k.ve[3]
33	    po, ro = (bank[i][:].rearrange("p (h c) -> p h c", h=2) for i in (6, 2))
34	    with k.section("o_first") as ends:
35	        for h in range(2):
36	            made.up(qkv.project(k, 0, h, bank[h]))
37	        nc.tensor.wait_ge(raw.sem, 3)
38	        made.up(qkv.swap(k, bank[0], 0))
39	        qkv.values(k, 0, 0, bank[2])
40	        nc.tensor.wait_ge(raw.sem, 5)
41	        made.up(qkv.swap(k, bank[1], 1))
42	        made.up(qkv.values(k, 0, 1, bank[2]))
43	        made.up(qkv.project(k, 1, 0, bank[3]))
44	        nc.tensor.wait_ge(turned.sem, 6)
45	        score(k, soft, 0, 0)
46	        score(k, soft, 1, 1)
47	        soft.turn(0)
48	        mix(k, soft, 0, 0, po, mixed)
49	        nc.tensor.wait_ge(*soft.copied_at(0))
50	        soft.turn(1)
51	        nc.tensor.wait_ge(soft.recip.sem, 2)
52	        nc.tensor.wait_ge(raw.sem, 6)
53	        for h in range(2):
54	            for u in range(2):
55	                ins = soft.spread(ro[:, h, u * P : (u + 1) * P], u, h)
56	        mixed.up(ins)
57	        mix(k, soft, 1, 1, po, mixed)
~~~

The lines answer it: o_pT uses slot i % 2, so i = 2 takes 163 to 165 KB (o_sgA slabs 0 to 3) and i = 3 takes 165 to 167 KB (slabs 4 to 7), and gates(0, 1), (1, 3), (3, 4) and (4, 5) clash with them. Does one order with b_close B, both late parts and spread before what overwrites them pass?

The message names b_close.add reading b_x1B (94 to 94.5 KB) after o_wu6 (67 + 24 = 91 to 95 KB) was loaded there. The change put o_loads.hidden "u" (src/schedule.py line 107) ahead of b_close.add B (line 110); e_keys(4, 8) at line 106 likewise overwrites b_vecB and the spread B vectors, which lie at 12 to 17 KB. The same reorder breaks two more lifetimes. o_out.spread (line 98) writes bank 7, filled by rest (line 97) and read by second (line 105). gates before late[2].turn put o_sgA slabs 0 to 2 at 163 KB + 512 j, where o_pT slot 0 is then written; gates(3, 4) and gates(4, 5) overwrite o_pT slots 0 and 1 before their mixes.

~~~diff
--- a/src/schedule.py
+++ b/src/schedule.py
@@ -94,8 +94,8 @@
         o_attend.first(k)
         o_out.project(k, "A")
         scatter(m, 0, got["A"], out["A"])
+        o_out.spread(k)
         o_attend.rest(k)
-        o_out.spread(k)
         e_keys.run(k, 0, 4)
         e_loads.past(k, "k", 3, 4, gate=(k.pe[1], 1))
         o_out.add(k, "A")
@@ -103,22 +103,20 @@
         o_out.flip(k, "A")
         gather(m, 2, t["o_hgA"][:], t["o_htA"][:])
         o_attend.second(k)
+        late[2].score()
+        b_close.add(k, "B")
+        b_close.norm(k, "B")
+        late[2].turn()
         e_keys.run(k, 4, 8, by_act=True)
+        late[2].mix()
+        late[3].score()
         o_loads.hidden(k, "u", range(8), gate=(k.pe[0], 1))
         o_loads.down(k, 2, 8)
-        o_ffn.gates(k, 0, 1)
-        b_close.add(k, "B")
-        b_close.norm(k, "B")
-        late[2].score()
-        o_ffn.gates(k, 1, 3)
-        late[2].turn()
-        late[3].score()
-        o_ffn.gates(k, 3, 4)
-        late[2].mix()
+        o_ffn.gates(k, 0, 2)
         late[3].turn()
-        o_ffn.gates(k, 4, 5)
+        o_ffn.gates(k, 2, 4)
         late[3].mix()
-        o_ffn.gates(k, 5, 6)
+        o_ffn.gates(k, 4, 6)
         o_out.project(k, "B")
         scatter(m, 1, got["B"], out["B"])
     y0 = {n: k.nc.dram_tensor(f"y0{n}", [8, 128, g.width], BF) for n, g in GROUPS}
~~~

The read of b_x1B should no longer conflict with o_wu6, since the close of B precedes the loads of o_wu. The olmo1 part likely runs through with right values. The check likely passes; the reordered end of group_b, whose tiles were not all read, is the remaining risk.

~~~text
tile_stack_bertl_olmo1_exaone.py: 41 modules, 1793 lines
Relative error of output 0 in the simulator: 3.572e-03
Relative error of output 1 in the simulator: 6.363e-03
Relative error of output 2 in the simulator: 9.200e-03
1 passed
~~~

The fix was run again with one part left out at a time (lines of the changed kernel):
- src/schedule.py:97: needed; without it: E   concourse.bass_interp.WorkerFailure: Worker process crashed during simulation: 7 (exit code 1)
- src/schedule.py:98: needed; without it: E   AssertionError: relative error 4.437585e-01 > 2e-2 in output 1
- src/schedule.py:106: needed; without it: E   concourse.bass_interp.WorkerFailure: Worker process crashed during simulation: 1 (exit code 1), 2 (exit code 1), 4 (exit code 1), 5 (exit code 1), 6 (exit code 1), 7 (exit code 1), 8 (exit code 1)
- src/schedule.py:107: needed; without it: E   AssertionError: relative error 4.315440e+00 > 2e-2 in output 1
- src/schedule.py:109: needed; without it: E   concourse.bass_interp.WorkerFailure: Worker process crashed during simulation: 1 (exit code 1), 2 (exit code 1), 3 (exit code 1), 4 (exit code 1), 5 (exit code 1), 6 (exit code 1), 7 (exit code 1)
- src/schedule.py:119: needed; without it: E   concourse.bass_interp.WorkerFailure: Worker process crashed during simulation: 1 (exit code 1), 3 (exit code 1), 4 (exit code 1), 5 (exit code 1), 7 (exit code 1), 8 (exit code 1)
- src/schedule.py:121: needed; without it: E   concourse.bass_interp.WorkerFailure: Worker process crashed during simulation: 2 (exit code 1), 3 (exit code 1), 4 (exit code 1), 5 (exit code 1), 8 (exit code 1)

## Why

In src/schedule.py the change puts o_loads.hidden "u" ahead of the close of group B. Tile o_wu6 (91 to 95 KB) covers b_x1B at 94 KB, and the first run stopped in b_close.add with that pair named. The same reorder lets e_kT2 cover b_vecB before the close, spread write bank 7 between rest and second, and gates write o_sgA on bytes of o_pT. One patch reordered all of these calls and the check passed. With only line 98 left out, spread also stayed after rest and output 1 was wrong, which fits the bank 7 clash; the runs do not isolate the e_kT2 and o_sgA clashes. The failing order loaded o_wu6 before b_close.add B read b_x1B on shared bytes; the earlier source and the passing version put that close first.

Read before the verdict: src/bertl/plan.py:1-40, src/schedule.py:1-80, src/common/arena.py:1-30, src/olmo1/attend.py:58-118.
